# Will this change to a Trainium2 kernel pass its check?

The kernel runs 3 model parts in a row (dinov, qwen, clip) on the 8 cores of one Trainium2 chip. It is written with Tile and Bass and kept as a source tree under src/, which a build step joins into one file. The check builds it, runs it in the instruction-level simulator with the race detector on, and compares the outputs with a reference. The source before the change passes.

## The change

~~~diff
--- a/src/main.py
+++ b/src/main.py
@@ -8,7 +8,8 @@
 from src.dinov.kernel import run as run_dinov
 from src.dinov.plan import plan as plan_dinov
 from src.dinov.common import input_shard_spec as spec_dinov
-from src.qwen.kernel import tile_qwen25_bias_two_layers_t640_kernel as run_qwen
+from src.qwen.kernel import run as run_qwen
+from src.qwen.plan import plan as plan_qwen
 from src.qwen.kernel import input_shard_spec as spec_qwen
 from src.clip.main import tile_clip_text_quick_two_layers_t640_kernel as run_clip
 from src.clip.main import input_shard_spec as spec_clip
@@ -40,13 +41,13 @@
     return x
 def tile_stack_dinov_qwen_clip_kernel(tc, ins, outs):
     exchange = Exchange(tc)
-    for i, (name, run, spec, shape) in enumerate(LAYERS):
-        mine = {k[len(name) + 1 :]: v for k, v in ins.items() if k.startswith(name + "_")}
-        if i:
-            mine["x"] = hand_on(tc, name, outs[i - 1], shape, spec().get("x"))
-            run(tc, mine, [outs[i]])
-        else:
-            with contextlib.ExitStack() as stack:
-                arena = Arena(tc, stack, [consts.plan(), plan_dinov()])
-                run(tc, arena.layers[name], exchange, consts.Consts(tc.nc, arena.layers["shared"]), mine, outs[i])
+    mine = {name: {k[len(name) + 1 :]: v for k, v in ins.items() if k.startswith(name + "_")} for name, *_ in LAYERS}
+    with contextlib.ExitStack() as stack:
+        arena = Arena(tc, stack, [consts.plan(), plan_dinov(), plan_qwen()])
+        shared = consts.Consts(tc.nc, arena.layers["shared"])
+        run_dinov(tc, arena.layers["dinov"], exchange, shared, mine["dinov"], outs[0])
+        mine["qwen"]["x"] = hand_on(tc, "qwen", outs[0], LAYERS[1][3], None)
+        run_qwen(tc, arena.layers["qwen"], exchange, shared, mine["qwen"], outs[1])
+    mine["clip"]["x"] = hand_on(tc, "clip", outs[1], LAYERS[2][3], None)
+    run_clip(tc, mine["clip"], [outs[2]])
 
--- a/src/qwen/attn.py
+++ b/src/qwen/attn.py
@@ -1,6 +1,7 @@
 from types import SimpleNamespace
+from src.common.consts import EPS
 from src.qwen.common import (
-    ACTF, ALU, BF16, CHUNKS, CT, D, E, EPS, F32, HQ, KT, NEG, N_CORES, OT, P, PT, ROWS, RP, RT, SCALE, T,
+    ACTF, ALU, BF16, CHUNKS, CT, D, E, F32, HQ, KT, NEG, N_CORES, OT, P, PT, ROWS, RP, RT, SCALE, T,
 )
 from src.qwen.sched import Need
 from src.qwen.comm import gather_h2, kv_exchange, kv_slots
@@ -12,16 +13,16 @@
 HEAT_TURN, HEAT_MIX = 3, 2
 def rstd_by_table(cx, name, total, n):
     nc = cx.nc
-    r = cx.work.tile([total.shape[0], n], F32, name=name, tag="rstd", bufs=2)
+    r = cx.tile("rstd", [total.shape[0], n], F32, name)
     nc.scalar.activation(out=r[:], in_=total, func=ACTF.Ln, scale=1.0 / D, bias=cx.eps[:total.shape[0], 0:1])
     nc.scalar.activation(out=r[:], in_=r[:], func=ACTF.Exp, scale=-0.5)
     return r[:]
 def rstd_by_pow(cx, name, total):
     nc = cx.nc
-    r = cx.work.tile([OT, 2], F32, name=name, tag="rcol", bufs=2)
+    r = cx.tile("rcol", [OT, 2], F32, name)
     nc.vector.tensor_scalar(out=r[:, 0:1], in0=total, scalar1=1.0 / D, scalar2=EPS, op0=ALU.mult, op1=ALU.add)
     nc.gpsimd.tensor_tensor(out=r[:, 1:2], in0=r[:, 0:1], in1=cx.mhalf[:], op=ALU.pow)
-    dg = cx.work.tile([OT, OT], F32, name=name + "_d", tag="rdiag", bufs=2)
+    dg = cx.tile("rdiag", [OT, OT], F32, name + "_d")
     nc.vector.tensor_scalar_mul(dg[:], cx.ident32[:OT, :OT], r[:, 1:2])
     yield 0, 1500
     ps = cx.bank(name + "_b", F32, 1, 0)
@@ -31,8 +32,8 @@
 def first_norm(cx, ch):
     nc = cx.nc
     xin = cx.xin[ch]
-    sq = cx.wts.tile([PT, D], BF16, name=f"sq{ch}", tag=f"wd{2 + ch}")
-    r = cx.work.tile([PT, 4], F32, name=f"r0_{ch}", tag="r0", bufs=2)
+    sq = cx.tile(f"sq{ch}", [PT, D], BF16)
+    r = cx.tile("r0", [PT, 4], F32, f"r0_{ch}")
     nc.scalar.activation(out=sq[:], in_=xin[:], func=ACTF.Square, accum_out=r[:, 0:1])
     nc.scalar.activation(out=r[:, 1:2], in_=r[:, 0:1], func=ACTF.Ln, scale=1.0 / D, bias=cx.eps[:PT])
     nc.scalar.activation(out=r[:, 2:3], in_=r[:, 1:2], func=ACTF.Exp, scale=-0.5)
@@ -42,12 +43,12 @@
         mm = nc.tensor.transpose(xps[:, k * PT:(k + 1) * PT], xin[:, k:D:KT], cx.ident[:PT, :PT])
     passed(cx, ("x", 0, ch, 0), mm)
     view = xps[:, :KT * PT].rearrange("p (k t) -> p k t", t=PT)
-    h1 = cx.work.tile([P, KT, PT], BF16, name=f"h1_0_{ch}", tag="h1", bufs=2)
+    h1 = cx.tile("h1", [P, KT, PT], BF16, f"h1_0_{ch}")
     for ks in (slice(0, 6), slice(6, 12)):
         nc.vector.tensor_tensor(out=h1[:, ks], in0=view[:, ks], in1=cx.gpk[:, ks].unsqueeze(2).to_broadcast([P, 6, PT]), op=ALU.mult)
     yield 1000, 300
-    tables = cx.work.tile([P, 3, PT], F32, name=f"tab{ch}", tag="tab", bufs=2)
-    inv = cx.work.tile([P, PT], BF16, name=f"inv{ch}", tag="inv", bufs=2)
+    tables = cx.tile("tab", [P, 3, PT], F32, f"tab{ch}")
+    inv = cx.tile("inv", [P, PT], BF16, f"inv{ch}")
     def finish():
         ps = cx.bank(f"ps_r{ch}", F32, 0, 0)
         for i in (1, 0):
@@ -67,7 +68,7 @@
     yield 400, 0
 def rstd_of(cx, x, name, by_table):
     nc = cx.nc
-    sq = cx.work.tile([P, KT, OT], BF16, name=name + "_sq", tag="osend", bufs=2)
+    sq = cx.tile("osend", [P, KT, OT], BF16, name + "_sq")
     nc.scalar.activation(out=sq[:], in_=x[:], func=ACTF.Square)
     yield 0, 800
     ps = cx.bank(name + "_ps", F32, 0 if by_table else 1, 0)
@@ -84,7 +85,7 @@
 def scaled(cx, out, x, r, gain, ks):
     nc = cx.nc
     n = ks.stop - ks.start
-    t = cx.work.tile([P, KT, OT], F32, name="nrm", tag="nrm", bufs=1)
+    t = cx.tile("nrm", [P, KT, OT], F32)
     nc.vector.tensor_tensor(out=t[:, ks], in0=x[:, ks], in1=r.unsqueeze(1).to_broadcast([P, n, OT]), op=ALU.mult)
     nc.vector.tensor_tensor(out=out, in0=t[:, ks], in1=gain[:, ks].unsqueeze(2).to_broadcast([P, n, OT]), op=ALU.mult)
 def later_norm(cx, l, ch):
@@ -101,7 +102,7 @@
     half = E // 2
     shape = [half, heads, PT]
     cos, sin = tables[:, 0].unsqueeze(1), tables[:, 1].unsqueeze(1)
-    a, b = (cx.work.tile([P, heads, PT], F32, name=n, tag=f"{n}{heads}", bufs=1) for n in ("ropea", "ropeb"))
+    a, b = (cx.tile(f"{n}{heads}", [P, heads, PT], F32, n) for n in ("ropea", "ropeb"))
     nc.vector.tensor_tensor(out=b[:half], in0=src[half:], in1=sin[half:].to_broadcast(shape), op=ALU.mult)
     nc.vector.tensor_tensor(out=b[half:], in0=src[:half], in1=sin[:half].to_broadcast(shape), op=ALU.mult)
     nc.vector.tensor_tensor(out=a[:], in0=src, in1=cos.to_broadcast([P, heads, PT]), op=ALU.mult)
@@ -131,7 +132,7 @@
     cx.drv.post("kv", l, ch, wait=WAIT_KV if l else 5000)
 def queries(cx, l, ch):
     nc, w, h1 = cx.nc, cx.w[l], cx.h1[ch]
-    qT = cx.work.tile([P, HQ, PT], BF16, name=f"qT{l}_{ch}", tag="qT", bufs=2)
+    qT = cx.tile("qT", [P, HQ, PT], BF16, f"qT{l}_{ch}")
     cx.qT[ch] = qT[:].rearrange("p h t -> p (h t)")
     for part in range(2):
         ps = cx.bank(f"ps_q{l}_{ch}_{part}", F32, l, ch)
@@ -156,24 +157,24 @@
         self.keys = self.n * CT
         self.blocks = [(at, min(P, self.keys - at)) for at in range(0, self.keys, P)]
         self.full = sum(size == P for at, size in self.blocks)
-        self.pT = cx.work.tile([P, T // P, ROWS], BF16, name=f"pT{l}_{ch}", tag="pT", bufs=1)
+        self.pT = cx.tile("pT", [P, T // P, ROWS], BF16, f"pT{l}_{ch}")
         self.p, self.top, self.max_of, self.s = {}, {}, {}, None
     def score(self, r):
         cx, nc, l, ch, n = self.cx, self.cx.nc, self.l, self.ch, self.n
         if n > 1 or r % 2 == 0:
-            self.s = cx.score.tile([P, CHUNKS, 512], F32, name=f"ps_s{l}_{ch}_{r}", tag="s")
+            self.s = cx.psum("s", [P, CHUNKS, 512], F32, f"ps_s{l}_{ch}_{r}")
         s = self.s if n > 1 else self.s[:, r % 2:r % 2 + 1]
         for c in range(n):
             mm = nc.tensor.matmul(s[:RP, c, :CT], cx.qT[ch][:, r * RP:(r + 1) * RP], cx.kT[:, c * CT:(c + 1) * CT], start=True, stop=True)
         passed(cx, ("s", l, ch, r), mm)
         mask = cx.mask[:, 0:r + 2:r + 1, :] if n > 1 else cx.mask[:, 1 + r:2 + r, :]
-        sm = cx.work.tile([RP, CHUNKS, CT], F32, name=f"sm{l}_{ch}_{r}", tag="sm", bufs=2)
-        self.top[r] = top = cx.work.tile([RP, 4], F32, name=f"top{l}_{ch}_{r}", tag="top", bufs=4)
+        sm = cx.tile("sm", [RP, CHUNKS, CT], F32, f"sm{l}_{ch}_{r}")
+        self.top[r] = top = cx.tile("top", [RP, 4], F32, f"top{l}_{ch}_{r}")
         if n == 1 and r % 2:
             cx.tc.declare_no_dep(mm.ins, self.max_of[r - 1].ins.name, reason="the two score tiles are on banks of their own")
         self.max_of[r] = nc.vector.tensor_tensor_reduce(out=sm[:, :n], in0=s[:RP, :n, :CT], in1=mask, scale=-SCALE, scalar=-2 * NEG,
                                        op0=ALU.add, op1=ALU.min, accum_out=top[:, 0:1])
-        self.p[r] = p = cx.work.tile([RP, T], BF16, name=f"p{l}_{ch}_{r}", tag="p", bufs=2)
+        self.p[r] = p = cx.tile("p", [RP, T], BF16, f"p{l}_{ch}_{r}")
         nc.scalar.activation(out=p[:, :self.keys], in_=sm[:, :n].rearrange("p c t -> p (c t)"), func=ACTF.Exp,
                              bias=top[:, 0:1], scale=-1.0, accum_out=top[:, 1:2])
     def normalize(self, r):
@@ -224,14 +225,14 @@
     ps = cx.bank(f"ps_mix{l}_{ch}", F32, l, ch)
     for b, (at, size) in enumerate(blocks):
         nc.tensor.matmul(ps[:, :ROWS], cx.v[:size, b, :], sx.pT[:size, b, :], start=b == 0, stop=b == len(blocks) - 1)
-    mix = cx.work.tile([P, HQ, PT], BF16, name=f"mix{l}_{ch}", tag="mix", bufs=2)
+    mix = cx.tile("mix", [P, HQ, PT], BF16, f"mix{l}_{ch}")
     nc.scalar.copy(mix[:].rearrange("p h t -> p (h t)"), ps[:, :ROWS])
     cx.mix[ch] = mix
     heat(cx, HEAT_MIX)
     yield 246 * len(blocks), 700
 def project(cx, l, ch):
     nc, w, mix = cx.nc, cx.w[l], cx.mix[ch]
-    send = cx.work.tile([P, KT, OT], BF16, name=f"osend{l}_{ch}", tag="osend", bufs=2)
+    send = cx.tile("osend", [P, KT, OT], BF16, f"osend{l}_{ch}")
     recv = cx.orecv[ch]
     x = cx.x[ch]
     for i in range(2):
@@ -251,7 +252,7 @@
 def ffn_input(cx, l, ch, by_table=False):
     r = yield from rstd_of(cx, cx.x[ch], f"n2_{l}_{ch}", by_table)
     n = cx.split[ch]
-    h2 = cx.work.tile([P, n, KT // n, OT], BF16, name=f"h2_{l}_{ch}", tag="h2", bufs=2)
+    h2 = cx.tile("h2", [P, n, KT // n, OT], BF16, f"h2_{l}_{ch}")
     every = cx.h2in[ch]
     for i in range(n):
         scaled(cx, h2[:, i], cx.x[ch], r, g_m(cx, l), slice(i * KT // n, (i + 1) * KT // n))
@@ -259,11 +260,11 @@
     cx.h2[ch] = lambda k: every[:, k * n // KT, :, k % (KT // n), :]
 def landing(cx, l, ch, pair):
     n = cx.split[ch] = 3 if l == ch == 0 else 1
-    cx.orecv[ch] = cx.work.tile([P, KT, OT], BF16, name=f"orecv{l}_{ch}", tag="orecv", bufs=2)
-    cx.h2in[ch] = cx.big.tile([P, n, N_CORES, KT // n, OT], BF16, name=f"h2all{l}_{ch}", tag="h2all", bufs=2)
+    cx.orecv[ch] = cx.tile("orecv", [P, KT, OT], BF16, f"orecv{l}_{ch}")
+    cx.h2in[ch] = cx.tile("h2all", [P, n, N_CORES, KT // n, OT], BF16, f"h2all{l}_{ch}")
     outs = [*kv_slots(cx, ch), cx.orecv[ch][:], *(cx.h2in[ch][:, i] for i in range(n))]
     if pair:
-        cx.h1in[ch] = cx.work.tile([P, 2, KT, OT], BF16, name=f"h1_{l}_{ch}", tag="h1", bufs=2)
+        cx.h1in[ch] = cx.tile("h1", [P, 2, KT, OT], BF16, f"h1_{l}_{ch}")
         outs.append(cx.h1in[ch][:, 1])
     return outs, 2 + n + pair
 def chain(cx, l, ch):
--- a/src/qwen/common.py
+++ b/src/qwen/common.py
@@ -17,7 +17,6 @@
 F = 8960 // N_CORES
 FT = 9
 SCALE = 0.088388348
-EPS = 1e-6
 NEG = -1.0e37
 def fw(m):
     return min(P, F - m * P)
--- a/src/qwen/ffn.py
+++ b/src/qwen/ffn.py
@@ -12,7 +12,7 @@
     return lambda k: t[:, k, at:at + fw(m)]
 def gate_up(cx, l, ch):
     nc, w, h2 = cx.nc, cx.w[l], cx.h2[ch]
-    hid = cx.big.tile([P, FT, CT], BF16, name=f"hid{l}_{ch}", tag="hid", bufs=1)
+    hid = cx.tile("hid", [P, FT, CT], BF16, f"hid{l}_{ch}")
     parts = range(KT // QUANTUM)
     both = ("gate", "up")
     order = [(m, which, part) for m in range(FT) for which in both for part in parts]
@@ -22,14 +22,14 @@
     for m, which, part in order:
         n, cols = fw(m), tile_cols(w, which, m)
         if part == 0:
-            banks[m, which] = cx.ffn.tile([P, 512], F32, name=f"ps_{which}{l}_{ch}_{m}", tag="f")
+            banks[m, which] = cx.psum("f", [P, 512], F32, f"ps_{which}{l}_{ch}_{m}")
         ps = banks[m, which][:n, :CT]
         for k in range(part * QUANTUM, (part + 1) * QUANTUM):
             mm = nc.tensor.matmul(ps, cols(k), h2(k), start=k == 0, stop=k == KT - 1)
             if k == 0 and which == "gate":
                 passed(cx, ("g", l, ch, m), mm)
         if part == parts[-1] and which == "gate":
-            th = ths[m] = cx.work.tile([P, CT], F32, name="th", tag="th", bufs=2)
+            th = ths[m] = cx.tile("th", [P, CT], F32)
             nc.scalar.activation(out=th[:n], in_=ps, func=ACTF.Tanh, scale=0.5)
             nc.vector.tensor_scalar(out=th[:n], in0=th[:n], scalar1=0.5, scalar2=0.5, op0=ALU.mult, op1=ALU.add)
             nc.vector.tensor_tensor(out=th[:n], in0=th[:n], in1=ps, op=ALU.mult)
@@ -43,13 +43,13 @@
     yin = cx.yin[ch]
     take = add_piece if l + 1 < LAYERS else finish_piece
     for i, (lo, hi) in enumerate(PIECES):
-        send = cx.big.tile([P, N_CORES, hi - lo, OT], BF16, name=f"ysend{l}_{ch}_{lo}", tag="ysend", bufs=2)
+        send = cx.tile("ysend", [P, N_CORES, hi - lo, OT], BF16, f"ysend{l}_{ch}_{lo}")
         for m in range(lo, hi):
             if solo:
                 solo_down_tile(cx, l, ch, m, send, m - lo)
                 yield FT * 164, 0
                 continue
-            ps = cx.ffn.tile([P, 512], F32, name=f"ps_y{l}_{ch}_{m}", tag="f")
+            ps = cx.psum("f", [P, 512], F32, f"ps_y{l}_{ch}_{m}")
             for k in range(FT):
                 n = last if k == FT - 1 else P
                 mm = nc.tensor.matmul(ps[:, :CT], w.down[m // 3][:n, k, (m % 3) * P:(m % 3 + 1) * P], hid[:n, k, :],
@@ -63,7 +63,7 @@
         scatter_y(cx, yin[i], send[:])
         cx.drv.spawn(take(cx, l, ch, i, yin[i]), rank=0, wait=FIRST_WAIT if l == ch == 0 and hi == KT else 5200)
 def y_landing(cx, l, ch):
-    whole = cx.big.tile([P, N_CORES * KT * OT], BF16, name=f"yrecv{l}_{ch}", tag="yrecv", bufs=1)
+    whole = cx.tile("yrecv", [P, N_CORES * KT * OT], BF16, f"yrecv{l}_{ch}")
     cx.yin[ch] = []
     for lo, hi in PIECES:
         part = whole[:, N_CORES * lo * OT:N_CORES * hi * OT]
@@ -74,7 +74,7 @@
     lo, hi = PIECES[i]
     n = (hi - lo) * OT
     flat = recv.rearrange("p r m t -> p r (m t)")
-    s = cx.work.tile([P, 4, n], F32, name="ysum", tag="ysum", bufs=1)
+    s = cx.tile("ysum", [P, 4, n], F32)
     nc.vector.tensor_tensor(out=s[:], in0=flat[:, 0:4], in1=flat[:, 4:8], op=ALU.add)
     nc.vector.tensor_tensor(out=s[:, 0:2], in0=s[:, 0:2], in1=s[:, 2:4], op=ALU.add)
     nc.vector.tensor_tensor(out=s[:, 0], in0=s[:, 0], in1=s[:, 1], op=ALU.add)
@@ -85,17 +85,16 @@
     if PIECES[i][1] == KT:
         cx.drv.post("y", l, ch, wait=3200)
     yield 0, 0
-OUT_PARTS = ("wo0", "wo1", "wq00", "wq01")
 OUT_GROUPS = (((0, 1, 2, 3),), ((0,), (1,), (2, 3)))
 def out_landing(cx):
-    tiles = [cx.wts.tile([P, N_CORES, (hi - lo) * P], BF16, name=f"every{lo}", tag=tag) for tag, (lo, hi) in zip(OUT_PARTS, PIECES)]
+    tiles = [cx.tile(f"every{lo}", [P, N_CORES, (hi - lo) * P], BF16) for lo, hi in PIECES]
     cx.every = [[t[at:at + OT] for t in tiles] for at in (0, 64)]
     return [t[:, 1:] for half in cx.every for t in half], sum(len(g) for g in OUT_GROUPS)
 def finish_piece(cx, l, ch, i, recv):
     nc = cx.nc
     lo, hi = PIECES[i]
     group = next(g for g in OUT_GROUPS[ch] if i in g)
-    xb = cx.work.tile([P, hi - lo, OT], BF16, name=f"xb{ch}_{i}", tag="xb", bufs=4)
+    xb = cx.tile("xb", [P, hi - lo, OT], BF16, f"xb{ch}_{i}")
     sum_piece(cx, ch, i, recv, out=xb[:].rearrange("p m t -> p (m t)"))
     yield 0, 0 if ch and hi == KT else 2000
     yield Need("out link")
@@ -115,7 +114,7 @@
             if core.rank == 0:
                 for j in group:
                     cols = slice(PIECES[j][0] * P, PIECES[j][1] * P)
-                    out = cx.outs[0][ch * CT:(ch + 1) * CT, cols].rearrange("(r t) d -> t r d", t=OT)
+                    out = cx.out[ch * CT:(ch + 1) * CT, cols].rearrange("(r t) d -> t r d", t=OT)
                     nc.sync.dma_start(out=out, in_=cx.every[ch][j])
     if hi == KT:
         cx.drv.post("out", ch, wait=4000)
--- a/src/qwen/kernel.py
+++ b/src/qwen/kernel.py
@@ -1,10 +1,8 @@
 from types import SimpleNamespace
-import concourse.bass as bass
 from concourse import mybir
-from src.qwen.common import CHUNKS, ENG, F32, LAYERS, P
+from src.qwen.common import CHUNKS, ENG, F32, LAYERS, OT, P, PT
 from src.qwen.sched import Driver, Need
-from src.common.exchange import Exchange
-from src.qwen.setup import alloc, consts, identity, load_params, load_positions, load_rope, load_x, params, rope_tables
+from src.qwen.setup import alloc, zero_fills, load_params, load_positions, load_rope, load_x, params, rope_tables
 from src.qwen.prefetch import load_kv, plan
 from src.qwen.attn import chain, landing
 from src.qwen.ffn import down, gate_up, out_landing, y_landing
@@ -53,12 +51,12 @@
 def heat(cx, n, cols=512):
     if not cx.early or not n:
         return
-    junk = cx.ffn.tile([P, 512], F32, name=f"junk{cx.nc.next_id()}", tag="f")
+    junk = cx.psum("f", [P, 512], F32, f"junk{cx.nc.next_id()}")
     for _ in range(n):
         cx.nc.tensor.matmul(junk[:, :cols], cx.ones[:], cx.ones[:, 0:1].to_broadcast([P, cols]), start=True, stop=True)
 def bank(cx, name, dt, l, ch):
-    pool, tag = (cx.ffn, "f") if cx.early and l == ch == 0 else (cx.att, "m")
-    return pool.tile([P, 2048 // mybir.dt.size(dt)], dt, name=name, tag=tag)
+    slot = "f" if cx.early and l == ch == 0 else "m"
+    return cx.psum(slot, [P, 2048 // mybir.dt.size(dt)], dt, name)
 def after_setup(cx):
     rope_tables(cx)
     yield 200, 0
@@ -70,11 +68,13 @@
     yield Need(*event)
     yield from gen
 ARRIVALS = {("wkv", 0): 6000, ("wkv", 1): 12300, ("wq", 0): 11300, ("wq", 1): 13800, ("wq", 2): 16000, ("wq", 3): 18500}
-def context(tc, ins, outs):
-    cx = SimpleNamespace(tc=tc, nc=tc.nc, ins=ins, outs=outs)
+def context(tc, tiles, exchange, consts, ins, out):
+    cx = SimpleNamespace(tc=tc, nc=tc.nc, ins=ins, out=out, tile=tiles.tile, psum=tiles.bank)
+    cx.ident, cx.ones, cx.ones32, cx.eps = consts.ident, consts.ones, consts.ones_f, consts.eps
+    cx.ident32, cx.mhalf = consts.ident_f[0:PT, 0:PT], consts.minus_half[0:OT]
     cx.early = True
     cx.drv = Driver(idle=lambda now, until: warm(cx, now, until))
-    cx.exchange = Exchange(tc)
+    cx.exchange = exchange
     cx.plan, cx.loads, cx.lanes = plan(), [], []
     cx.sets = []
     cx.w = [SimpleNamespace(q={}, gate=[], up=[], down=[]) for _ in range(LAYERS)]
@@ -82,28 +82,18 @@
         setattr(cx, name, {})
     cx.bank = lambda *args: bank(cx, *args)
     return cx
-def tile_qwen25_bias_two_layers_t640_kernel(tc, ins, outs):
+def run(tc, tiles, exchange, consts, ins, out):
     nc = tc.nc
-    cx = context(tc, ins, outs)
-    with (
-        tc.tile_pool(name="keep", bufs=1) as cx.keep,
-        tc.tile_pool(name="wts", bufs=1) as cx.wts,
-        tc.tile_pool(name="work", bufs=1) as cx.work,
-        tc.tile_pool(name="big", bufs=1) as cx.big,
-        tc.tile_pool(name="ffn", bufs=4, space=bass.MemoryType.PSUM) as cx.ffn,
-        tc.psum_pool(name="score", bufs=1) as cx.score,
-        tc.psum_pool(name="att", bufs=2) as cx.att,
-        tc.manual_schedule(engines={ENG.PE, ENG.Activation, ENG.DVE, ENG.Pool}),
-    ):
+    cx = context(tc, tiles, exchange, consts, ins, out)
+    with tc.manual_schedule(engines={ENG.PE, ENG.Activation, ENG.DVE, ENG.Pool}):
         alloc(cx)
         load_x(cx, 0)
         load_kv(cx, 0)
         load_rope(cx)
         nc.scalar.preload_act_table_set("natural_log_exp_and_others")
-        identity(cx)
         load_params(cx)
         load_positions(cx)
-        consts(cx)
+        zero_fills(cx)
         relink(cx, *(landing(cx, 0, ch, pair=False) for ch in range(CHUNKS)))
         cx.drv.expect(ARRIVALS)
         cx.drv.spawn(after_setup(cx), rank=0, wait=6400)
--- /dev/null
+++ b/src/qwen/plan.py
@@ -0,0 +1,33 @@
+from src.common.arena import Plan
+def plan():
+    p = Plan("qwen")
+    at = p.row(
+        "kept", "down:passes", mask=3200, kT=1280, vT=1280, v=1280, prm=192, gpk=32, rope=640, pos=64, prows=256
+    )
+    at = p.row(at, "down:last", x0=1920, x1=1920)
+    p.row(
+        at, "chains:passes", rstd=(160, 2), r0=(32, 2), inv=(160, 2), top=(32, 4), rcol=(32, 2), rdiag=(160, 2),
+        ropea1=320, ropeb1=320,
+    )
+    at = p.row("early", "chains:last", xb=(320, 4))
+    p.row(at, "chains:passes", sm=(2560, 2), pT=4800, ropea3=960)
+    at = p.row("queue", "down:passes", wk=3072, wv=3072, wq10=4608, wq11=4608)
+    p.row(at, "last:start", every8=4096)
+    p.row(at + 4608, "last:start", every10=4096)
+    at = p.row(at, "down:passes", wq00=4608, wq01=4608)
+    p.row(at, "down:last", wgate0=6144, wup0=6144)
+    at = p.row("late", "chains:last", hid=5760, h2all=(7680, 2), yrecv=7680, ysend=(2560, 2), ysum=2560)
+    p.row(at, "chains:passes", h2=(960, 2))
+    at = p.row("wide", "chains:passes", h1=(1920, 2), tab=(960, 2), qT=(960, 2), nrm=1920)
+    p.row(at, "last:start", every0=8192)
+    p.row(at + 9216, "last:start", every4=8192)
+    at = p.row(at, "down:passes", wo0=9216, wo1=9216)
+    for i, slots in enumerate((dict(xin0=3072), dict(xin1=3072), dict(sq0=3072, cs=1024), dict(sq1=3072, brow=2048))):
+        p.row(at + 6912 * i, "down:chains", **slots)
+    at = p.row(at, "passes:last", wd0=6912, wd1=6912, wd2=6912, wd3=6912)
+    p.row(at, "chains:last", wgate1=6144, wup1=6144, wgate4=2304, wup4=2304)
+    at = p.row("right", "chains:last", wgate2=6144, wup2=6144, wgate3=6144, wup3=6144, th=(1280, 2))
+    p.row(at, "chains:passes", orecv=(960, 2), ropeb3=960, p=(1280, 2), mix=(960, 2), osend=(960, 2))
+    p.banks(0, "chains:last", f=(1, 4), s=2, m=(1, 2))
+    return p
+
--- a/src/qwen/prefetch.py
+++ b/src/qwen/prefetch.py
@@ -23,14 +23,14 @@
     cx.loads.append(section)
 def load_kv(cx, l, anchor=None):
     w = cx.w[l]
-    w.kv = [cx.wts.tile([P, KT, E], BF16, name=f"w{i}{l}", tag=f"w{i}") for i in "kv"]
+    w.kv = [cx.tile(f"w{i}", [P, KT, E], BF16, f"w{i}{l}") for i in "kv"]
     for i, t in zip("kv", w.kv):
         load(cx, t, [(t[:], by_row(cx, f"w_{i}", l))], anchor, window=4 if l else None)
 def load_q(cx, l, parts, anchor=None):
     w = cx.w[l]
     for part in parts:
         for half in range(2):
-            t = cx.wts.tile([P, KT // 2, 3 * E], BF16, name=f"wq{l}_{part}{half}", tag=f"wq{part}{half}")
+            t = cx.tile(f"wq{part}{half}", [P, KT // 2, 3 * E], BF16, f"wq{l}_{part}{half}")
             src = by_row(cx, "w_q", l)[:, half * 6:half * 6 + 6, part * 3 * E:(part + 1) * 3 * E]
             load(cx, t, [(t[:, k:k + 3], src[:, k:k + 3]) for k in (0, 3)], anchor, window=4 if l else None)
             w.q[part, half] = t
@@ -38,7 +38,7 @@
     w = cx.w[l]
     w.o = []
     for i in range(2):
-        t = cx.wts.tile([P, HQ, D // 2], BF16, name=f"wo{l}_{i}", tag=f"wo{i}")
+        t = cx.tile(f"wo{i}", [P, HQ, D // 2], BF16, f"wo{l}_{i}")
         src = by_row(cx, "w_o", l)[:, :, i * D // 2:(i + 1) * D // 2]
         load(cx, t, [(t[:, h:h + 2], src[:, h:h + 2]) for h in range(0, HQ, 2)], anchor, window=4 if l else None)
         w.o.append(t)
@@ -46,7 +46,7 @@
     w = cx.w[l]
     cols = slice(2 * i * P, min(F, (2 * i + 2) * P))
     for name in ("gate", "up"):
-        t = cx.wts.tile([P, KT, cols.stop - cols.start], BF16, name=f"w{name}{l}_{i}", tag=f"w{name}{i}")
+        t = cx.tile(f"w{name}{i}", [P, KT, cols.stop - cols.start], BF16, f"w{name}{l}_{i}")
         src = by_row(cx, f"w_{name}", l)[:, :, cols]
         load(cx, t, [(t[:, k:k + 6], src[:, k:k + 6]) for k in (0, 6)], anchor, window=None if l == i == 0 else 4)
         getattr(w, name).append(t)
@@ -54,7 +54,7 @@
     w, src = cx.w[l], cx.ins["w_down"][l]
     full = (FT - 1) * P
     cols = slice(i * 3 * P, (i + 1) * 3 * P)
-    t = cx.wts.tile([P, FT, 3 * P], BF16, name=f"wd{l}_{i}", tag=f"wd{i}")
+    t = cx.tile(f"wd{i}", [P, FT, 3 * P], BF16, f"wd{l}_{i}")
     rows = src[:full, cols].rearrange("(k p) n -> p k n", p=P)
     load(cx, t, [(t[:, k:k + 4, :], rows[:, k:k + 4]) for k in (0, 4)] + [(t[:F - full, FT - 1, :], src[full:, cols])], anchor)
     w.down.append(t)
--- a/src/qwen/setup.py
+++ b/src/qwen/setup.py
@@ -1,8 +1,7 @@
 import numpy as np
-from concourse.masks import make_identity
 from src.common.topology import arms
 from src.qwen.common import (
-    ALU, BF16, CHUNKS, CT, D, E, ENG, EPS, F32, HQ, KT, LAYERS, NEG, N_CORES, OT, P, PT, RP, RT, SYNC, T,
+    ALU, BF16, CHUNKS, CT, D, E, ENG, F32, HQ, KT, LAYERS, NEG, N_CORES, OT, P, PT, RP, RT, SYNC, T,
 )
 def position_table():
     table = np.zeros((N_CORES, RP, RT + N_CORES), np.float32)
@@ -15,29 +14,22 @@
             table[c, :, RT + b] = OT * (c ^ b)
     return table
 def alloc(cx):
-    pool = cx.keep
-    cx.ident = pool.tile([P, P], BF16, name="ident")
-    cx.ones = pool.tile([P, P], BF16, name="ones")
-    cx.ident32 = pool.tile([PT, PT], F32, name="ident32")
-    cx.ones32 = pool.tile([PT, P], F32, name="ones32")
-    cx.mhalf = pool.tile([OT, 1], F32, name="mhalf")
-    cx.eps = pool.tile([P, 1], F32, name="eps")
-    cx.prm = pool.tile([P, 2 * LAYERS * KT], F32, name="prm")
-    cx.gpk = pool.tile([P, KT], BF16, name="gpk")
-    cx.brow = cx.big.tile([P, (HQ + 2) * E], BF16, name="brow", tag="hid", bufs=1)
-    cx.rope = pool.tile([P, CHUNKS, 2, PT], BF16, name="rope")
-    cx.mask = pool.tile([RP, 1 + RT, CT], BF16, name="mask")
-    cx.kT = pool.tile([P, T], BF16, name="kT")
-    cx.vT = pool.tile([P, T], BF16, name="vT")
-    cx.v = pool.tile([P, T // P, E], BF16, name="v")
-    cx.cs = pool.tile([PT, CHUNKS, 4, E // 2], BF16, name="cs")
-    cx.pos = pool.tile([RP, RT + N_CORES], F32, name="pos")
-    cx.rows = pool.tile([P, P], BF16, name="prows")
-    cx.x = [pool.tile([P, KT, OT], F32, name=f"x{ch}") for ch in range(CHUNKS)]
+    cx.prm = cx.tile("prm", [P, 2 * LAYERS * KT], F32)
+    cx.gpk = cx.tile("gpk", [P, KT], BF16)
+    cx.brow = cx.tile("brow", [P, (HQ + 2) * E], BF16)
+    cx.rope = cx.tile("rope", [P, CHUNKS, 2, PT], BF16)
+    cx.mask = cx.tile("mask", [RP, 1 + RT, CT], BF16)
+    cx.kT = cx.tile("kT", [P, T], BF16)
+    cx.vT = cx.tile("vT", [P, T], BF16)
+    cx.v = cx.tile("v", [P, T // P, E], BF16)
+    cx.cs = cx.tile("cs", [PT, CHUNKS, 4, E // 2], BF16)
+    cx.pos = cx.tile("pos", [RP, RT + N_CORES], F32)
+    cx.rows = cx.tile("prows", [P, P], BF16)
+    cx.x = [cx.tile(f"x{ch}", [P, KT, OT], F32) for ch in range(CHUNKS)]
 def load_x(cx, ch, anchor=None):
     nc, tc = cx.nc, cx.tc
     rows = cx.ins["x"].rearrange("(h t) d -> t h d", h=CHUNKS)
-    cx.xin[ch] = cx.wts.tile([PT, D], BF16, name=f"xin{ch}", tag=f"wd{ch}")
+    cx.xin[ch] = cx.tile(f"xin{ch}", [PT, D], BF16)
     for core in arms(tc, ENG.SP):
         for here, there in sides(core):
             inst = nc.sync.dma_start(out=cx.xin[ch][here, :], in_=rows[there, ch, :])
@@ -76,20 +68,12 @@
     return cx.prm[:, l * KT:(l + 1) * KT]
 def g_m(cx, l):
     return cx.prm[:, (LAYERS + l) * KT:(LAYERS + l + 1) * KT]
-def identity(cx):
+def zero_fills(cx):
     nc = cx.nc
-    make_identity(nc, cx.ident[:])
     nc.vector.memset(cx.brow[:], 0.0)
-    nc.vector.memset(cx.ones[:], 1.0)
     nc.vector.memset(cx.rows[64:, :], 0.0)
-def consts(cx):
-    nc = cx.nc
-    nc.vector.memset(cx.eps[:], EPS)
-    nc.vector.memset(cx.ones32[:], 1.0)
-    nc.vector.memset(cx.mhalf[:], -0.5)
     nc.vector.memset(cx.mask[:, 0, :], 0.0)
     nc.vector.memset(cx.v[:], 0.0)
-    nc.vector.tensor_copy(cx.ident32[:], cx.ident[:PT, :PT])
 def params(cx):
     nc = cx.nc
     ps = cx.bank("ps_prm", BF16, 0, 1)
@@ -110,7 +94,7 @@
     nc.vector.tensor_scalar_mul(cx.rope[half:, :, 1], view[half:, :, 1], -1.0)
 def masks(cx):
     nc = cx.nc
-    both = cx.work.tile([RP, 2, N_CORES, OT], F32, name="steps", tag="sm", bufs=2)
+    both = cx.tile("sm", [RP, 2, N_CORES, OT], F32, "steps")
     step, keys = both[:, 0], both[:, 1]
     nc.gpsimd.iota(step, pattern=[[0, N_CORES], [1, OT]], base=0, channel_multiplier=0, allow_small_or_imprecise_dtypes=True)
     nc.vector.tensor_tensor(out=keys, in0=step, in1=cx.pos[:, RT:].unsqueeze(2).to_broadcast([RP, N_CORES, OT]), op=ALU.add)
--- a/src/qwen/solo.py
+++ b/src/qwen/solo.py
@@ -9,11 +9,11 @@
 def solo_gate_up(cx, l, ch):
     nc, w = cx.nc, cx.w[l]
     h2, gathered = cx.h2[ch], cx.h2in[ch]
-    hid = cx.hid[ch] = cx.big.tile([P, FT, CT], BF16, name=f"hid{l}_{ch}", tag="hid", bufs=1)
+    hid = cx.hid[ch] = cx.tile("hid", [P, FT, CT], BF16, f"hid{l}_{ch}")
     for m in range(FT):
         n = fw(m)
-        th = cx.work.tile([P, CT], F32, name="th", tag="th", bufs=2)
-        banks = [cx.ffn.tile([P, 512], F32, name=f"ps_{which}{l}_{ch}_{m}", tag="f") for which in ("gate", "up")]
+        th = cx.tile("th", [P, CT], F32)
+        banks = [cx.psum("f", [P, 512], F32, f"ps_{which}{l}_{ch}_{m}") for which in ("gate", "up")]
         gate, up = (bank[:n, :CT] for bank in banks)
         summed, bent, out = semaphores(cx)
         reads = [w.gate[m // 2], w.up[m // 2], gathered]
@@ -38,7 +38,7 @@
     last = F - (FT - 1) * P
     cols = slice(m % 3 * P, (m % 3 + 1) * P)
     summed, _, out = semaphores(cx)
-    ps = cx.ffn.tile([P, 512], F32, name=f"ps_y{l}_{ch}_{m}", tag="f")
+    ps = cx.psum("f", [P, 512], F32, f"ps_y{l}_{ch}_{m}")
     with cx.tc.tile_critical(name=f"down{l}_{ch}_{m}", done={(summed, 1): [hid, w], (out, 1): [ps, send]}):
         for k in range(FT):
             n = last if k == FT - 1 else P
~~~

## Review

The diff moves the qwen tiles, apart from the constants it now shares, from tile pools into a plan built with the class Plan of src/common/arena.py. How does that file place a row, compare the phases of two slots, order a slot's reuse, and lay out the banks?

~~~text
$ cat -n src/common/arena.py | sed -n '1,80p'
1	import math
2	from concourse import mybir
3	from src.common.names import P
4	STAGES = (
5	    "ln1", "attend", "oproj", "gates", "down",
6	    "chains", "passes", "last",
7	    "start", "rest",
8	)
9	BANK_BYTES = 2048
10	SIZES = {
11	    "shared": 1600,
12	    "kept": 12544,
13	    "small": 1376,
14	    "early": 12288,
15	    "queue": 36864,
16	    "late": 38656,
17	    "wide": 72640,
18	    "right": 36864,
19	}
20	AREAS, END = {}, 0
21	for _name, _size in SIZES.items():
22	    AREAS[_name] = END
23	    END += _size
24	class Slot:
25	    def __init__(self, start, size, bufs, life):
26	        first, _, last = life.partition(":")
27	        self.start, self.size, self.bufs, self.end = start, size, bufs, start + size * bufs
28	        self.first, self.last = STAGES.index(first), STAGES.index(last or first)
29	    def meets(self, other):
30	        bytes_meet = self.start < other.end and other.start < self.end
31	        return bytes_meet and self.first <= other.last and other.first <= self.last
32	class Plan:
33	    def __init__(self, layer):
34	        self.layer, self.sbuf, self.psum = layer, {}, {}
35	    def row(self, at, life, **slots):
36	        return self._row(self.sbuf, AREAS.get(at, at), life, slots)
37	    def banks(self, at, life, **slots):
38	        return self._row(self.psum, at, life, slots)
39	    def _row(self, space, at, life, slots):
40	        for name, size in slots.items():
41	            assert name not in space, f"{self.layer}: slot {name} is planned twice"
42	            size, bufs = size if isinstance(size, tuple) else (size, 1)
43	            space[name] = Slot(at, size, bufs, life)
44	            at = space[name].end
45	        return at
46	def check(plans, space, end):
47	    slots = [(f"{p.layer}.{name}", s) for p in plans for name, s in getattr(p, space).items()]
48	    for i, (name, s) in enumerate(slots):
49	        assert s.end <= end, f"{space}: {name} ends at {s.end}, behind {end}"
50	        for other, o in slots[:i]:
51	            assert not s.meets(o), f"{space}: {name} ({s.start}-{s.end}) and {other} ({o.start}-{o.end}) meet"
52	class Tiles:
53	    def __init__(self, arena, plan):
54	        self.arena, self.plan = arena, plan
55	    def _tile(self, pool, space, unit, slot, shape, dtype, name):
56	        s = space[slot]
57	        size = math.prod(shape[1:]) * mybir.dt.size(dtype)
58	        assert shape[0] <= P and size <= s.size * unit, f"{self.plan.layer}.{slot}: {shape} needs {size} bytes"
59	        tag = f"{self.plan.layer}_{slot}"
60	        return pool.tile(shape, dtype, name=name or tag, tag=tag, bufs=s.bufs, offset=s.start * unit)
61	    def tile(self, slot, shape, dtype, name=None):
62	        return self._tile(self.arena.sbuf, self.plan.sbuf, 1, slot, shape, dtype, name)
63	    def bank(self, slot, shape, dtype, name=None):
64	        return self._tile(self.arena.psum, self.plan.psum, BANK_BYTES, slot, shape, dtype, name)
65	class Arena:
66	    def __init__(self, tc, stack, plans):
67	        check(plans, "sbuf", END)
68	        check(plans, "psum", 8)
69	        self.sbuf = stack.enter_context(tc.sbuf_pool(name="sbuf", bufs=1, reuse_waits="tile"))
70	        self.psum = stack.enter_context(tc.psum_pool(name="psum", bufs=1, reuse_waits="tile"))
71	        self.layers = {p.layer: Tiles(self, p) for p in plans}
~~~

Rows place slots from an area's start or a given byte; check refuses two slots that meet both in bytes and in stages, and both pools are opened with reuse_waits set to tile. The diff moves the memsets of brow and rows from identity, ahead of load_params, to zero_fills after it. Which tiles and partitions does load_params write?

~~~text
$ cat -n src/qwen/setup.py | sed -n '28,107p'
28	    cx.rope = pool.tile([P, CHUNKS, 2, PT], BF16, name="rope")
29	    cx.mask = pool.tile([RP, 1 + RT, CT], BF16, name="mask")
30	    cx.kT = pool.tile([P, T], BF16, name="kT")
31	    cx.vT = pool.tile([P, T], BF16, name="vT")
32	    cx.v = pool.tile([P, T // P, E], BF16, name="v")
33	    cx.cs = pool.tile([PT, CHUNKS, 4, E // 2], BF16, name="cs")
34	    cx.pos = pool.tile([RP, RT + N_CORES], F32, name="pos")
35	    cx.rows = pool.tile([P, P], BF16, name="prows")
36	    cx.x = [pool.tile([P, KT, OT], F32, name=f"x{ch}") for ch in range(CHUNKS)]
37	def load_x(cx, ch, anchor=None):
38	    nc, tc = cx.nc, cx.tc
39	    rows = cx.ins["x"].rearrange("(h t) d -> t h d", h=CHUNKS)
40	    cx.xin[ch] = cx.wts.tile([PT, D], BF16, name=f"xin{ch}", tag=f"wd{ch}")
41	    for core in arms(tc, ENG.SP):
42	        for here, there in sides(core):
43	            inst = nc.sync.dma_start(out=cx.xin[ch][here, :], in_=rows[there, ch, :])
44	            if anchor is not None:
45	                tc.add_manual_dep(inst.ins, anchor.ins.name, SYNC, reason="behind the first chunk's loads")
46	def sides(core):
47	    c = core.rank
48	    return [(slice(i * OT, (i + 1) * OT), slice(who * OT, (who + 1) * OT)) for i, who in enumerate((c, c ^ 1))]
49	def load_rope(cx):
50	    nc, tc = cx.nc, cx.tc
51	    nc.scalar.dma_start(out=cx.gpk[:], in_=cx.ins["g_a"][0].rearrange("(p k) -> p k", k=KT))
52	    cos, sin = (cx.ins[name].rearrange("(h t) d -> t h d", h=CHUNKS) for name in ("cos", "sin"))
53	    for core in arms(tc, ENG.Activation):
54	        for here, there in sides(core):
55	            nc.scalar.dma_start(out=cx.cs[here, :, 0, :], in_=cos[there, :, :])
56	            nc.scalar.dma_start(out=cx.cs[here, :, 2, :], in_=sin[there, :, :])
57	def load_positions(cx):
58	    nc, tc = cx.nc, cx.tc
59	    pos = nc.inline_tensor(position_table(), name="positions")
60	    for core in arms(tc, ENG.Pool):
61	        nc.gpsimd.dma_start(out=cx.pos[:], in_=pos[core.rank])
62	B_Q = 2 * LAYERS * KT
63	B_K = B_Q + LAYERS * HQ
64	B_V = B_K + LAYERS
65	def load_params(cx):
66	    nc = cx.nc
67	    at = 0
68	    for name in ("b_k", "b_v", "b_q"):
69	        row = cx.ins[name][0:1, :]
70	        nc.gpsimd.dma_start(out=cx.brow[0:1, at:at + row.shape[1]], in_=row)
71	        at += row.shape[1]
72	    for name, at in (("b_k", B_K), ("b_v", B_V), ("b_q", B_Q), ("g_m", LAYERS * KT), ("g_a", 0)):
73	        src = cx.ins[name].rearrange("l (k p) -> (l k) p", p=P)
74	        nc.gpsimd.dma_start(out=cx.rows[at:at + src.shape[0], :], in_=src)
75	def g_a(cx, l):
76	    return cx.prm[:, l * KT:(l + 1) * KT]
77	def g_m(cx, l):
78	    return cx.prm[:, (LAYERS + l) * KT:(LAYERS + l + 1) * KT]
79	def identity(cx):
80	    nc = cx.nc
81	    make_identity(nc, cx.ident[:])
82	    nc.vector.memset(cx.brow[:], 0.0)
83	    nc.vector.memset(cx.ones[:], 1.0)
84	    nc.vector.memset(cx.rows[64:, :], 0.0)
85	def consts(cx):
86	    nc = cx.nc
87	    nc.vector.memset(cx.eps[:], EPS)
88	    nc.vector.memset(cx.ones32[:], 1.0)
89	    nc.vector.memset(cx.mhalf[:], -0.5)
90	    nc.vector.memset(cx.mask[:, 0, :], 0.0)
91	    nc.vector.memset(cx.v[:], 0.0)
92	    nc.vector.tensor_copy(cx.ident32[:], cx.ident[:PT, :PT])
93	def params(cx):
94	    nc = cx.nc
95	    ps = cx.bank("ps_prm", BF16, 0, 1)
96	    nc.tensor.transpose(ps[:, :B_Q], cx.rows[:B_Q, :], cx.ident[:B_Q, :B_Q])
97	    nc.vector.tensor_copy(cx.prm[:], ps[:, :B_Q])
98	def rope_tables(cx):
99	    nc = cx.nc
100	    half = E // 2
101	    both = cx.cs[:].rearrange("p c (i j) e -> p c i j e", i=2)
102	    nc.vector.tensor_copy(both[:, :, :, 1], both[:, :, :, 0])
103	    ps = cx.bank("ps_rope", BF16, 0, 1)
104	    view = ps[:, :2 * CHUNKS * PT].rearrange("p (c i t) -> p c i t", c=CHUNKS, i=2)
105	    for ch in range(CHUNKS):
106	        for i in range(2):
107	            nc.tensor.transpose(view[:, ch, i], cx.cs[:, ch, 2 * i:2 * i + 2, :].rearrange("p a e -> p (a e)"), cx.ident[:PT, :PT])
~~~

load_params writes brow only in partition 0 by gpsimd DMA and rows from partition 0 to B_V plus LAYERS; the diff's zero_fills then clears all of brow, rows from 64, mask row 0 and v. Who reads brow, rows and the shared constants, and with which partitions?

~~~text
$ grep -rnE 'brow|cx\.rows|\.ones32|cx\.ones\b|mhalf|ident32|ones_f|minus_half|ident_f|EPS\b|def hand_on|class Consts|b_[qkv]\b' src
src/qwen/common.py:20:EPS = 1e-6
src/qwen/setup.py:5:    ALU, BF16, CHUNKS, CT, D, E, ENG, EPS, F32, HQ, KT, LAYERS, NEG, N_CORES, OT, P, PT, RP, RT, SYNC, T,
src/qwen/setup.py:20:    cx.ones = pool.tile([P, P], BF16, name="ones")
src/qwen/setup.py:21:    cx.ident32 = pool.tile([PT, PT], F32, name="ident32")
src/qwen/setup.py:22:    cx.ones32 = pool.tile([PT, P], F32, name="ones32")
src/qwen/setup.py:23:    cx.mhalf = pool.tile([OT, 1], F32, name="mhalf")
src/qwen/setup.py:27:    cx.brow = cx.big.tile([P, (HQ + 2) * E], BF16, name="brow", tag="hid", bufs=1)
src/qwen/setup.py:35:    cx.rows = pool.tile([P, P], BF16, name="prows")
src/qwen/setup.py:68:    for name in ("b_k", "b_v", "b_q"):
src/qwen/setup.py:70:        nc.gpsimd.dma_start(out=cx.brow[0:1, at:at + row.shape[1]], in_=row)
src/qwen/setup.py:72:    for name, at in (("b_k", B_K), ("b_v", B_V), ("b_q", B_Q), ("g_m", LAYERS * KT), ("g_a", 0)):
src/qwen/setup.py:74:        nc.gpsimd.dma_start(out=cx.rows[at:at + src.shape[0], :], in_=src)
src/qwen/setup.py:82:    nc.vector.memset(cx.brow[:], 0.0)
src/qwen/setup.py:83:    nc.vector.memset(cx.ones[:], 1.0)
src/qwen/setup.py:84:    nc.vector.memset(cx.rows[64:, :], 0.0)
src/qwen/setup.py:87:    nc.vector.memset(cx.eps[:], EPS)
src/qwen/setup.py:88:    nc.vector.memset(cx.ones32[:], 1.0)
src/qwen/setup.py:89:    nc.vector.memset(cx.mhalf[:], -0.5)
src/qwen/setup.py:92:    nc.vector.tensor_copy(cx.ident32[:], cx.ident[:PT, :PT])
src/qwen/setup.py:96:    nc.tensor.transpose(ps[:, :B_Q], cx.rows[:B_Q, :], cx.ident[:B_Q, :B_Q])
src/qwen/attn.py:3:    ACTF, ALU, BF16, CHUNKS, CT, D, E, EPS, F32, HQ, KT, NEG, N_CORES, OT, P, PT, ROWS, RP, RT, SCALE, T,
src/qwen/attn.py:22:    nc.vector.tensor_scalar(out=r[:, 0:1], in0=total, scalar1=1.0 / D, scalar2=EPS, op0=ALU.mult, op1=ALU.add)
src/qwen/attn.py:23:    nc.gpsimd.tensor_tensor(out=r[:, 1:2], in0=r[:, 0:1], in1=cx.mhalf[:], op=ALU.pow)
src/qwen/attn.py:25:    nc.vector.tensor_scalar_mul(dg[:], cx.ident32[:OT, :OT], r[:, 1:2])
src/qwen/attn.py:28:    nc.tensor.matmul(ps[:, :OT], cx.ones32[:OT], dg[:], start=True, stop=True)
src/qwen/attn.py:54:            nc.tensor.matmul(ps[:, i * PT:(i + 1) * PT], r[:, 2 + i:3 + i].to_broadcast([PT, P]), cx.ident32[:], start=True, stop=True)
src/qwen/attn.py:59:    bias = {name: (cx.brow[:, i * E:(i + 1) * E], inv[:]) for i, name in enumerate(order)}
src/qwen/attn.py:76:            nc.tensor.matmul(ps[:, :OT], cx.ones[:], sq[:, k, :], start=k == 0, stop=k == KT - 1)
src/qwen/attn.py:81:        nc.tensor.matmul(ps[:OT, 0:1], sq[:, k, :], cx.ones[:, 0:1], start=k == 0, stop=k == KT - 1)
src/qwen/attn.py:96:    whole = lambda i: (cx.rows[:], cx.ident[:, i:i + 1].to_broadcast([P, PT]))
src/qwen/kernel.py:18:        "b_q": (None, "hbm"),
src/qwen/kernel.py:19:        "b_k": (None, "hbm"),
src/qwen/kernel.py:20:        "b_v": (None, "hbm"),
src/qwen/kernel.py:58:        cx.nc.tensor.matmul(junk[:, :cols], cx.ones[:], cx.ones[:, 0:1].to_broadcast([P, cols]), start=True, stop=True)
src/main.py:23:def hand_on(tc, name, y, shape, spec):
src/common/consts.py:3:EPS = 1e-6
src/common/consts.py:6:    p.row("shared", "ln1:rest", ident=256, ident_f=512, ones=256, ones_f=512, eps=32, minus_half=32)
src/common/consts.py:8:class Consts:
src/common/consts.py:12:        self.ident_f, self.ones_f = (tiles.tile(n, [P, P], F32) for n in ("ident_f", "ones_f"))
src/common/consts.py:13:        self.eps, self.minus_half = (tiles.tile(n, [P, 1], F32) for n in ("eps", "minus_half"))
(66 lines in all)
~~~

From the diff, the biases b_k, b_v and b_q of layer 0 reach brow through load_params, and zero_fills now follows. Does the reference draw these biases as nonzero values?

~~~text
$ grep -rnE 'b_q|b_k|b_v|tol|bias|normal|zeros' reference.py
11:    return (shift + scale * jax.random.normal(key, shape, jnp.float32)).astype(jnp.bfloat16)
19:    return {'dinov_x': _draw(ks[0], (1152, 1536), 1.0, 0.0), 'dinov_g_a': _draw(ks[1], (1536,), 0.1, 1.0), 'dinov_b_a': _draw(ks[2], (1536,), 0.1, 0.0), 'dinov_w_q': _draw(ks[3], (1536, 1536), 0.03317, 0.0), 'dinov_b_q': _draw(ks[4], (1536,), 0.1, 0.0), 'dinov_w_k': _draw(ks[5], (1536, 1536), 0.03317, 0.0), 'dinov_b
21:def _ln(v, gain, bias, eps):
23:    return c * jax.lax.rsqrt(jnp.mean(c * c, axis=-1, keepdims=True) + eps) * gain + bias
33:def _dinov(x, g_a, b_a, w_q, b_q, w_k, b_k, w_v, b_v, w_o, b_o, ls_a, g_m, b_m, w_gate, b_gate, w_up, b_up, w_down, b_down, ls_m):
34:    x, g_a, b_a, w_q, b_q, w_k, b_k, w_v, b_v, w_o, b_o, ls_a, g_m, b_m, w_gate, b_gate, w_up, b_up, w_down, b_down, ls_m = (a.astype(jnp.float32) for a in (x, g_a, b_a, w_q, b_q, w_k, b_k, w_v, b_v, w_o, b_o, ls_a, g_m, b_m, w_gate, b_gate, w_up, b_up, w_down, b_down, ls_m))
36:    q = (h @ w_q + b_q).reshape(1152, 24, 1, 64)
37:    k = (h @ w_k + b_k).reshape(1152, 24, 64)
38:    val = (h @ w_v + b_v).reshape(1152, 24, 64)
51:def _qwen(x, g_a, w_q, b_q, w_k, b_k, w_v, b_v, w_o, g_m, w_gate, w_up, w_down, cos, sin):
52:    x, g_a, w_q, b_q, w_k, b_k, w_v, b_v, w_o, g_m, w_gate, w_up, w_down, cos, sin = (a.astype(jnp.float32) for a in (x, g_a, w_q, b_q, w_k, b_k, w_v, b_v, w_o, g_m, w_gate, w_up, w_down, cos, sin))
55:        q = (h @ w_q[i] + b_q[i]).reshape(640, 2, 6, 128)
56:        k = (h @ w_k[i] + b_k[i]).reshape(640, 2, 128)
57:        val = (h @ w_v[i] + b_v[i]).reshape(640, 2, 128)
72:def _clip(x, g_a, b_a, w_q, b_q, w_k, b_k, w_v, b_v, w_o, b_o, g_m, b_m, w_up, b_up, w_down, b_down):
73:    x, g_a, b_a, w_q, b_q, w_k, b_k, w_v, b_v, w_o, b_o, g_m, b_m, w_up, b_up, w_down, b_down = (a.astype(jnp.float32) for a in (x, g_a, b_a, w_q, b_q, w_k, b_k, w_v, b_v, w_o, b_o, g_m, b_m, w_up, b_up, w_down, b_down))
76:        q = (h @ w_q[i] + b_q[i]).reshape(640, 20, 1, 64)
77:        k = (h @ w_k[i] + b_k[i]).reshape(640, 20, 64)
78:        val = (h @ w_v[i] + b_v[i]).reshape(640, 20, 64)
92:def reference(dinov_x, dinov_g_a, dinov_b_a, dinov_w_q, dinov_b_q, dinov_w_k, dinov_b_k, dinov_w_v, dinov_b_v, dinov_w_o, dinov_b_o, dinov_ls_a, dinov_g_m, dinov_b_m, dinov_w_gate, dinov_b_gate, dinov_w_up, dinov_b_up, dinov_w_down, dinov_b_down, dinov_ls_m, qwen_g_a, qwen_w_q, qwen_b_q, qwen_w_k, qwen_b_k, qwen_w_v
93:    y0 = _dinov(dinov_x, dinov_g_a, dinov_b_a, dinov_w_q, dinov_b_q, dinov_w_k, dinov_b_k, dinov_w_v, dinov_b_v, dinov_w_o, dinov_b_o, dinov_ls_a, dinov_g_m, dinov_b_m, dinov_w_gate, dinov_b_gate, dinov_w_up, dinov_b_up, dinov_w_down, dinov_b_down, dinov_ls_m)
94:    y1 = _qwen(y0[:640, :1536], qwen_g_a, qwen_w_q, qwen_b_q, qwen_w_k, qwen_b_k, qwen_w_v, qwen_b_v, qwen_w_o, qwen_g_m, qwen_w_gate, qwen_w_up, qwen_w_down, qwen_cos, qwen_sin)
95:    y2 = _clip(y1[:640, :1280], clip_g_a, clip_b_a, clip_w_q, clip_b_q, clip_w_k, clip_b_k, clip_w_v, clip_b_v, clip_w_o, clip_b_o, clip_g_m, clip_b_m, clip_w_up, clip_b_up, clip_w_down, clip_b_down)
~~~

Brow is read at attn.py line 59 as the layer 0 bias operand, rows whole at line 96; qwen adds b_q, b_k, b_v per layer. The truncated line 19 of the reference did not show the qwen bias scale. What standard deviation does that line give qwen_b_q, qwen_b_k and qwen_b_v?

~~~text
$ cat -n reference.py | sed -n '8,70p'
8	kernel_name = 'stack_dinov_qwen_clip'
9	
10	def _draw(key, shape, scale, shift):
11	    return (shift + scale * jax.random.normal(key, shape, jnp.float32)).astype(jnp.bfloat16)
12	
13	def _angles(first, count, width, base):
14	    steps = base ** (-jnp.arange(0, width, 2, dtype=jnp.float32) / width)
15	    return jnp.arange(first, first + count, dtype=jnp.float32)[:, None] * steps[None, :]
16	
17	def setup_inputs():
18	    ks = jax.random.split(jax.random.key(0), 54)
19	    return {'dinov_x': _draw(ks[0], (1152, 1536), 1.0, 0.0), 'dinov_g_a': _draw(ks[1], (1536,), 0.1, 1.0), 'dinov_b_a': _draw(ks[2], (1536,), 0.1, 0.0), 'dinov_w_q': _draw(ks[3], (1536, 1536), 0.03317, 0.0), 'dinov_b_q': _draw(ks[4], (1536,), 0.1, 0.0), 'dinov_w_k': _draw(ks[5], (1536, 1536), 0.03317, 0.0), 'dinov_b_k': _draw(ks[6], (1536,), 0.1, 0.0), 'dinov_w_v': _draw(ks[7], (1536, 1536), 0.025516, 0.0), 'dinov_b_v': _draw(ks[8], (1536,), 0.1, 0.0), 'dinov_w_o': _draw(ks[9], (1536, 1536), 0.051031, 0.0), 'dinov_b_o': _draw(ks[10], (1536,), 0.1, 0.0), 'dinov_ls_a': _draw(ks[11], (1536,), 0.1, 0.8), 'dinov_g_m': _draw(ks[12], (1536,), 0.1, 1.0), 'dinov_b_m': _draw(ks[13], (1536,), 0.1, 0.0), 'dinov_w_gate': _draw(ks[14], (1536, 4096), 0.025516, 0.0), 'dinov_b_gate': _draw(ks[15], (4096,), 0.1, 0.0), 'dinov_w_up': _draw(ks[16], (1536, 4096), 0.025516, 0.0), 'dinov_b_up': _draw(ks[17],
20	
21	def _ln(v, gain, bias, eps):
22	    c = v - jnp.mean(v, axis=-1, keepdims=True)
23	    return c * jax.lax.rsqrt(jnp.mean(c * c, axis=-1, keepdims=True) + eps) * gain + bias
24	
25	def _rms(v, gain, eps):
26	    return v * jax.lax.rsqrt(jnp.mean(v * v, axis=-1, keepdims=True) + eps) * gain
27	
28	def _turn_qwen(v, cos, sin):
29	    n = cos.shape[-1]
30	    lo, hi, rest = (v[..., :n].copy(), v[..., n:2 * n].copy(), v[..., 2 * n:].copy())
31	    return jnp.concatenate([lo * cos - hi * sin, hi * cos + lo * sin, rest], axis=-1)
32	
33	def _dinov(x, g_a, b_a, w_q, b_q, w_k, b_k, w_v, b_v, w_o, b_o, ls_a, g_m, b_m, w_gate, b_gate, w_up, b_up, w_down, b_down, ls_m):
34	    x, g_a, b_a, w_q, b_q, w_k, b_k, w_v, b_v, w_o, b_o, ls_a, g_m, b_m, w_gate, b_gate, w_up, b_up, w_down, b_down, ls_m = (a.astype(jnp.float32) for a in (x, g_a, b_a, w_q, b_q, w_k, b_k, w_v, b_v, w_o, b_o, ls_a, g_m, b_m, w_gate, b_gate, w_up, b_up, w_down, b_down, ls_m))
35	    h = _ln(x, g_a, b_a, 1e-06)
36	    q = (h @ w_q + b_q).reshape(1152, 24, 1, 64)
37	    k = (h @ w_k + b_k).reshape(1152, 24, 64)
38	    val = (h @ w_v + b_v).reshape(1152, 24, 64)
39	    s = jnp.einsum('tkge,rke->kgtr', q, k) * 0.125
40	    mix = jnp.einsum('kgtr,rke->tkge', jax.nn.softmax(s, axis=-1), val).reshape(1152, 1536)
41	    y = mix @ w_o + b_o
42	    y = y * ls_a
43	    x = x + y
44	    h = _ln(x, g_m, b_m, 1e-06)
45	    hid = jax.nn.silu(h @ w_gate + b_gate) * (h @ w_up + b_up)
46	    y = hid @ w_down + b_down
47	    y = y * ls_m
48	    x = x + y
49	    return x.astype(jnp.bfloat16)
50	
51	def _qwen(x, g_a, w_q, b_q, w_k, b_k, w_v, b_v, w_o, g_m, w_gate, w_up, w_down, cos, sin):
52	    x, g_a, w_q, b_q, w_k, b_k, w_v, b_v, w_o, g_m, w_gate, w_up, w_down, cos, sin = (a.astype(jnp.float32) for a in (x, g_a, w_q, b_q, w_k, b_k, w_v, b_v, w_o, g_m, w_gate, w_up, w_down, cos, sin))
53	    for i in range(2):
54	        h = _rms(x, g_a[i], 1e-06)
55	        q = (h @ w_q[i] + b_q[i]).reshape(640, 2, 6, 128)
56	        k = (h @ w_k[i] + b_k[i]).reshape(640, 2, 128)
57	        val = (h @ w_v[i] + b_v[i]).reshape(640, 2, 128)
58	        q = _turn_qwen(q, cos[:, None, None, :], sin[:, None, None, :])
59	        k = _turn_qwen(k, cos[:, None, :], sin[:, None, :])
60	        s = jnp.einsum('tkge,rke->kgtr', q, k) * 0.088388348
61	        gap = jnp.arange(640)[:, None] - jnp.arange(640)[None, :]
62	        s = jnp.where(gap >= 0, s, -jnp.inf)
63	        mix = jnp.einsum('kgtr,rke->tkge', jax.nn.softmax(s, axis=-1), val).reshape(640, 1536)
64	        y = mix @ w_o[i]
65	        x = x + y
66	        h = _rms(x, g_m[i], 1e-06)
67	        hid = jax.nn.silu(h @ w_gate[i]) * (h @ w_up[i])
68	        y = hid @ w_down[i]
69	        x = x + y
70	    return x.astype(jnp.bfloat16)
~~~

The diff's hunks of kernel.py place zero_fills behind load_params and load_positions and hand one shared Exchange in. In which order do the emission steps stand after that, and which engines keep program order?

~~~text
$ cat -n src/qwen/kernel.py | sed -n '28,107p'
28	def main(cx):
29	    drv = cx.drv
30	    steps = [(l, ch) for l in range(LAYERS) for ch in range(CHUNKS)]
31	    for i, (l, ch) in enumerate(steps):
32	        yield Need("h2", l, ch)
33	        if i == 0:
34	            cx.early = False
35	            cx.nc.scalar.preload_act_table_set("exp_and_others")
36	        cx.exchange.settle()
37	        solo = i + 1 == len(steps)
38	        yield from (solo_gate_up if solo else gate_up)(cx, l, ch)
39	        if i == 0:
40	            yield Need("sent", 0, 1)
41	            relink(cx, y_landing(cx, l, ch))
42	        yield from down(cx, l, ch, solo)
43	        if l + 1 < LAYERS:
44	            yield Need("h2", *steps[i + 1])
45	            relink(cx, landing(cx, l + 1, ch, pair=True), y_landing(cx, *steps[i + 1]))
46	            drv.spawn(after(("y", l, ch), chain(cx, l + 1, ch)), rank=1)
47	        elif ch == 0:
48	            yield Need("h2", *steps[i + 1])
49	            relink(cx, y_landing(cx, *steps[i + 1]), out_landing(cx))
50	            drv.post("out link")
51	def warm(cx, now, until):
52	    heat(cx, int((until - now) * 0.85 / 213), 256)
53	def heat(cx, n, cols=512):
54	    if not cx.early or not n:
55	        return
56	    junk = cx.ffn.tile([P, 512], F32, name=f"junk{cx.nc.next_id()}", tag="f")
57	    for _ in range(n):
58	        cx.nc.tensor.matmul(junk[:, :cols], cx.ones[:], cx.ones[:, 0:1].to_broadcast([P, cols]), start=True, stop=True)
59	def bank(cx, name, dt, l, ch):
60	    pool, tag = (cx.ffn, "f") if cx.early and l == ch == 0 else (cx.att, "m")
61	    return pool.tile([P, 2048 // mybir.dt.size(dt)], dt, name=name, tag=tag)
62	def after_setup(cx):
63	    rope_tables(cx)
64	    yield 200, 0
65	    cx.drv.post("rope")
66	    yield 0, 4000
67	    params(cx)
68	    yield 100, 0
69	def after(event, gen):
70	    yield Need(*event)
71	    yield from gen
72	ARRIVALS = {("wkv", 0): 6000, ("wkv", 1): 12300, ("wq", 0): 11300, ("wq", 1): 13800, ("wq", 2): 16000, ("wq", 3): 18500}
73	def context(tc, ins, outs):
74	    cx = SimpleNamespace(tc=tc, nc=tc.nc, ins=ins, outs=outs)
75	    cx.early = True
76	    cx.drv = Driver(idle=lambda now, until: warm(cx, now, until))
77	    cx.exchange = Exchange(tc)
78	    cx.plan, cx.loads, cx.lanes = plan(), [], []
79	    cx.sets = []
80	    cx.w = [SimpleNamespace(q={}, gate=[], up=[], down=[]) for _ in range(LAYERS)]
81	    for name in ("xin", "h1", "qT", "mix", "h2", "hid", "h1in", "h2in", "orecv", "yin", "split"):
82	        setattr(cx, name, {})
83	    cx.bank = lambda *args: bank(cx, *args)
84	    return cx
85	def tile_qwen25_bias_two_layers_t640_kernel(tc, ins, outs):
86	    nc = tc.nc
87	    cx = context(tc, ins, outs)
88	    with (
89	        tc.tile_pool(name="keep", bufs=1) as cx.keep,
90	        tc.tile_pool(name="wts", bufs=1) as cx.wts,
91	        tc.tile_pool(name="work", bufs=1) as cx.work,
92	        tc.tile_pool(name="big", bufs=1) as cx.big,
93	        tc.tile_pool(name="ffn", bufs=4, space=bass.MemoryType.PSUM) as cx.ffn,
94	        tc.psum_pool(name="score", bufs=1) as cx.score,
95	        tc.psum_pool(name="att", bufs=2) as cx.att,
96	        tc.manual_schedule(engines={ENG.PE, ENG.Activation, ENG.DVE, ENG.Pool}),
97	    ):
98	        alloc(cx)
99	        load_x(cx, 0)
100	        load_kv(cx, 0)
101	        load_rope(cx)
102	        nc.scalar.preload_act_table_set("natural_log_exp_and_others")
103	        identity(cx)
104	        load_params(cx)
105	        load_positions(cx)
106	        consts(cx)
107	        relink(cx, *(landing(cx, 0, ch, pair=False) for ch in range(CHUNKS)))
~~~

Line 19 is cut before the qwen biases, so the bias scale stays unshown. The kernel order is load_params, load_positions, then zero_fills, all outside the driver. The diff also shares one Exchange between dinov and qwen: whose counts, relinks and settles does src/common/exchange.py keep across the two layers?

~~~text
$ cat -n src/common/exchange.py | sed -n '1,80p'
1	import concourse.bass as bass
2	from src.common.names import CORES, ENG
3	from src.common.topology import arms, arrivals, by_die, count
4	GROUPS = [list(range(CORES))]
5	class Exchange:
6	    def __init__(self, tc):
7	        self.tc, self.block, self.cc = tc, None, None
8	        self.unsettled = []
9	        self.owed = {}
10	        self.reading = []
11	    def open(self, landing, sems=0, kinds=(), reads=0):
12	        self.close()
13	        landing = [t if isinstance(t, bass.AP) else t[:] for t in landing]
14	        self.block = self.tc.collective(
15	            replica_groups=GROUPS, shared_outs=landing, sems=sems + len(kinds) + reads, alternate_barrier_sems=True
16	        )
17	        self.cc = self.block.__enter__()
18	        slots = list(self.cc.sems)
19	        self.free, self.kinds = slots[:sems], dict(zip(kinds, slots[sems:]))
20	        self.read_sems = slots[sems + len(kinds) :]
21	    def close(self):
22	        self.settle()
23	        self.settle_reads(0)
24	        if self.block:
25	            self.block.__exit__(None, None, None)
26	            self.block = None
27	    def _arrival(self, kind):
28	        return self.kinds[kind] if kind in self.kinds else self.take()
29	    def take(self):
30	        return self.free.pop(0)
31	    def broadcast(self, dst, src, later=False, **pattern):
32	        sem = self._arrival(None)
33	        gain = self.cc.remote_dma_broadcast_einops(dst, src, remote_sem=sem, **pattern)
34	        self.unsettled.append((self.cc, sem, gain, dst))
35	        if not later:
36	            self.settle()
37	    def settle(self):
38	        for cc, sem, gain, dst in self.unsettled:
39	            cc.wait_inc(sem, gain, acquire=[dst])
40	        self.unsettled.clear()
41	    def post(self, moves, landing, kind=None, sem=None, wait=True, then=None, sources=(), narrow=False):
42	        plan = [by_die(rank, moves(rank), narrow) for rank in range(CORES)]
43	        gains, sem, read = arrivals(plan), sem or self._arrival(kind), self._read_slot()
44	        alike = len(set(gains)) == 1 and not then
45	        for core in arms(self.tc, ENG.Pool, *([ENG.SP] if then else [])):
46	            if plan[core.rank]:
47	                self.cc.remote_dma_fused(self._transfers(core, plan[core.rank], sem), local_sem=read)
48	            else:
49	                self.cc.wait_entry_barrier(synchronizes=[])
50	            if wait and not alike:
51	                self._wait_here(core, sem, gains, landing, then)
52	        if read:
53	            (gain,) = {sum(count(engines) for engines, _ in sets) for sets in plan}
54	            self.reading.append((kind, read, gain, list(sources)))
55	        if wait and alike:
56	            self.cc.wait_inc(sem, gains[0], acquire=landing)
57	        if not wait:
58	            owed, there = self.owed.setdefault(sem, ([0] * CORES, []))
59	            owed[:] = [a + b for a, b in zip(owed, gains)]
60	            there += landing
61	    def arrive(self, sem):
62	        gains, landing = self.owed.pop(sem)
63	        for core in arms(self.tc, ENG.Pool):
64	            self._wait_here(core, sem, gains, landing, None)
65	    def _wait_here(self, core, sem, gains, landing, then):
66	        if gains[core.rank]:
67	            self.cc.wait_inc(sem, gains[core.rank], acquire=landing)
68	            if then:
69	                then()
70	    def _transfers(self, core, sets, sem):
71	        return [
72	            bass.RemoteDMATransfer(
73	                dma_engine_mask=engines,
74	                pieces=[([src], [core.dst(ap, r, sem, engines) for r, ap in dsts.items()]) for src, dsts in pieces],
75	            )
76	            for engines, pieces in sets
77	        ]
78	    def swap(self, *copies):
79	        src_of = lambda src, rank: src(rank) if callable(src) else src
80	        self.post(
~~~

The arena's pools carry reuse_waits set to tile, and wd0 now lies on the bytes of xin0 under another tag, as does qwen on dinov. Where do the libraries define reuse_waits and manual_schedule?

~~~text
$ grep -rnE 'reuse_waits|manual_schedule' lib/concourse
(library or docs, not printed)
~~~

The arena asserts that no two slots meet in bytes and stages, and the diff adds rows of qwen with stages from down to start. Which slots and banks does dinov plan, and until which stages do they live in the areas that qwen uses?

~~~text
$ grep -rnE 'p\.row|p\.banks|Plan\(|dict\(|[a-z0-9_]+=\(?[0-9]+' src/dinov/plan.py
3:    p = Plan("dinov")
4:    at = p.row("kept", "ln1:gates", x2=6912, gotA=2304, gotB=2304)
5:    p.row(at, "ln1:attend", zeros=1024)
6:    p.row(
7:        "small", "ln1:down", bias_qkv=32, ga=64, ba=32, head_rows=32, safe=32, scale=32, top=32, judge_tmp=128,
8:        any_unsafe=32, vec_rows=256, ffn_rows=256, vec=384, bo_ls=64,
10:    p.row("early", "ln1:down", w0=12288)
11:    p.row("queue", "ln1:gates", w1=12288, w2=12288, w3=12288)
12:    p.row("right", "ln1:oproj", woA=24576, woB=12288)
13:    p.row("right", "gates:down", w8=12288, w9=12288, w10=12288)
14:    at = p.row(
15:        "late", "ln1:attend", h=27648, w_qkv=13824, q01=2304, k01=2304, qk2=2304, kq2=2304, v=3584, mix=3456,
16:        mixA=2304, mixB=2304, inv=96, own_x=6144, ls_row=3072, mix_exact=3456,
18:    p.row(
19:        at, "ln1", xt0=3072, xt1=3072, xt2=3072, xt3=3072, xt4=3072, ln1_row=6144, bias_row=1152,
20:        sq_q01=2304, sq_k01=2304, sq_qk2=2304, stats=(96, 2), mv=(32, 2), rstd=(32, 2), xn=(3072, 2),
22:    at = p.row(at, "attend", exp0=2048, exp1=2048, exp2=2048, exp3=2048, exp4=2048, exp5=2048)
23:    p.row(
24:        at, "attend", x_q=6912, x_k=6912, x_joined=3072, x_top=32, x_shift=32, x_prob=2304, x_total=32,
25:        x_probT=2304, x_inv=32, x_unsafe=32,
27:    p.row(
28:        "late", "oproj:down", hid=9216, hid_got=9216, x2h=6912, rows0=1024, rows1=1024, rows2=1024, rows3=1024,
29:        rows4=512, rows5=512, every0=4096, every1=2048, every2=2048,
31:    p.row(
32:        "wide", "oproj:gates", h2all=6912, w4=12288, w5=12288, w6=12288, w7=12288, xb=1728, c=3456,
33:        rstd2=288, act=(1152, 3),
35:    p.row("wide", "down", y=(288, 3))
36:    p.banks(0, "ln1", turned0=1, turned1=1, pq01=(1, 2), pk01=(1, 2), pqk2=(1, 2))
37:    p.banks(0, "attend", score0=2, score1=2, acc=3, side=1)
38:    p.banks(0, "oproj:gates", b0=1, b1=1, b2=1, b3=1, b4=1, b5=1, b6=1, b7=1)
39:    p.banks(0, "down", down=(1, 5), turned=(1, 2))
~~~

Dinov's slots in kept, queue and wide that qwen overlaps from stage down end by gates, except y in wide at its start, while its down slots meet qwen rows from chains. Which operand does brow at attn.py line 59 supply, and for which layer?

~~~text
$ cat -n src/qwen/attn.py | sed -n '31,110p'
31	def first_norm(cx, ch):
32	    nc = cx.nc
33	    xin = cx.xin[ch]
34	    sq = cx.wts.tile([PT, D], BF16, name=f"sq{ch}", tag=f"wd{2 + ch}")
35	    r = cx.work.tile([PT, 4], F32, name=f"r0_{ch}", tag="r0", bufs=2)
36	    nc.scalar.activation(out=sq[:], in_=xin[:], func=ACTF.Square, accum_out=r[:, 0:1])
37	    nc.scalar.activation(out=r[:, 1:2], in_=r[:, 0:1], func=ACTF.Ln, scale=1.0 / D, bias=cx.eps[:PT])
38	    nc.scalar.activation(out=r[:, 2:3], in_=r[:, 1:2], func=ACTF.Exp, scale=-0.5)
39	    nc.scalar.activation(out=r[:, 3:4], in_=r[:, 1:2], func=ACTF.Exp, scale=0.5)
40	    xps = cx.bank(f"ps_x{ch}", BF16, 0, 0)
41	    for k in range(KT):
42	        mm = nc.tensor.transpose(xps[:, k * PT:(k + 1) * PT], xin[:, k:D:KT], cx.ident[:PT, :PT])
43	    passed(cx, ("x", 0, ch, 0), mm)
44	    view = xps[:, :KT * PT].rearrange("p (k t) -> p k t", t=PT)
45	    h1 = cx.work.tile([P, KT, PT], BF16, name=f"h1_0_{ch}", tag="h1", bufs=2)
46	    for ks in (slice(0, 6), slice(6, 12)):
47	        nc.vector.tensor_tensor(out=h1[:, ks], in0=view[:, ks], in1=cx.gpk[:, ks].unsqueeze(2).to_broadcast([P, 6, PT]), op=ALU.mult)
48	    yield 1000, 300
49	    tables = cx.work.tile([P, 3, PT], F32, name=f"tab{ch}", tag="tab", bufs=2)
50	    inv = cx.work.tile([P, PT], BF16, name=f"inv{ch}", tag="inv", bufs=2)
51	    def finish():
52	        ps = cx.bank(f"ps_r{ch}", F32, 0, 0)
53	        for i in (1, 0):
54	            nc.tensor.matmul(ps[:, i * PT:(i + 1) * PT], r[:, 2 + i:3 + i].to_broadcast([PT, P]), cx.ident32[:], start=True, stop=True)
55	        nc.scalar.copy(inv[:], ps[:, PT:2 * PT])
56	        nc.scalar.copy(tables[:, 2], ps[:, :PT])
57	        nc.vector.tensor_tensor(out=tables[:, :2], in0=cx.rope[:, ch], in1=ps[:, :PT].unsqueeze(1).to_broadcast([P, 2, PT]), op=ALU.mult)
58	    order = ["k", "v"] + [f"q{h}" for h in range(HQ)]
59	    bias = {name: (cx.brow[:, i * E:(i + 1) * E], inv[:]) for i, name in enumerate(order)}
60	    cx.h1[ch] = SimpleNamespace(at=lambda k: h1[:, k, :], rstd=tables[:, 2], tables=tables, bias=bias, finish=finish)
61	def residual(cx, ch):
62	    nc = cx.nc
63	    ps = cx.bank(f"ps_res{ch}", BF16, 0, 0)
64	    for k in range(KT):
65	        nc.tensor.transpose(ps[:, k * OT:(k + 1) * OT], cx.xin[ch][:OT, k * P:(k + 1) * P], cx.ident[:OT, :OT])
66	    nc.scalar.copy(cx.x[ch][:].rearrange("p k t -> p (k t)"), ps[:, :KT * OT])
67	    yield 400, 0
68	def rstd_of(cx, x, name, by_table):
69	    nc = cx.nc
70	    sq = cx.work.tile([P, KT, OT], BF16, name=name + "_sq", tag="osend", bufs=2)
71	    nc.scalar.activation(out=sq[:], in_=x[:], func=ACTF.Square)
72	    yield 0, 800
73	    ps = cx.bank(name + "_ps", F32, 0 if by_table else 1, 0)
74	    if by_table:
75	        for k in range(KT):
76	            nc.tensor.matmul(ps[:, :OT], cx.ones[:], sq[:, k, :], start=k == 0, stop=k == KT - 1)
77	        r = rstd_by_table(cx, name, ps[:, :OT], OT)
78	        yield 400, 700
79	        return r
80	    for k in range(KT):
81	        nc.tensor.matmul(ps[:OT, 0:1], sq[:, k, :], cx.ones[:, 0:1], start=k == 0, stop=k == KT - 1)
82	    yield 400, 300
83	    return (yield from rstd_by_pow(cx, name, ps[:OT, 0:1]))
84	def scaled(cx, out, x, r, gain, ks):
85	    nc = cx.nc
86	    n = ks.stop - ks.start
87	    t = cx.work.tile([P, KT, OT], F32, name="nrm", tag="nrm", bufs=1)
88	    nc.vector.tensor_tensor(out=t[:, ks], in0=x[:, ks], in1=r.unsqueeze(1).to_broadcast([P, n, OT]), op=ALU.mult)
89	    nc.vector.tensor_tensor(out=out, in0=t[:, ks], in1=gain[:, ks].unsqueeze(2).to_broadcast([P, n, OT]), op=ALU.mult)
90	def later_norm(cx, l, ch):
91	    h1 = cx.h1in[ch]
92	    r = yield from rstd_of(cx, cx.x[ch], f"n1_{l}_{ch}", by_table=False)
93	    scaled(cx, h1[:, 0], cx.x[ch], r, g_a(cx, l), slice(0, KT))
94	    cx.exchange.swap((h1[:, 1], h1[:, 0]))
95	    yield 0, WAIT_H1
96	    whole = lambda i: (cx.rows[:], cx.ident[:, i:i + 1].to_broadcast([P, PT]))
97	    cx.h1[ch] = SimpleNamespace(at=lambda k: h1[:, :, k, :], rstd=None, finish=None, tables=cx.rope[:, ch],
98	                                bias={**{f"q{h}": whole(B_Q + l * HQ + h) for h in range(HQ)}, "k": whole(B_K + l), "v": whole(B_V + l)})
99	def rope_into(cx, out, src, tables, heads):
100	    nc = cx.nc
101	    half = E // 2
102	    shape = [half, heads, PT]
103	    cos, sin = tables[:, 0].unsqueeze(1), tables[:, 1].unsqueeze(1)
104	    a, b = (cx.work.tile([P, heads, PT], F32, name=n, tag=f"{n}{heads}", bufs=1) for n in ("ropea", "ropeb"))
105	    nc.vector.tensor_tensor(out=b[:half], in0=src[half:], in1=sin[half:].to_broadcast(shape), op=ALU.mult)
106	    nc.vector.tensor_tensor(out=b[half:], in0=src[:half], in1=sin[:half].to_broadcast(shape), op=ALU.mult)
107	    nc.vector.tensor_tensor(out=a[:], in0=src, in1=cos.to_broadcast([P, heads, PT]), op=ALU.mult)
108	    nc.vector.tensor_tensor(out=out, in0=a[:], in1=b[:], op=ALU.add)
109	def keys_values(cx, l, ch):
110	    nc, w, h1 = cx.nc, cx.w[l], cx.h1[ch]
~~~

The search in lib listed tile_rust.pyi line 667 for manual_schedule and lines 787 to 815 for reuse_waits. Does a listed engine keep emission order with dependencies still tracked?

~~~text
$ cat -n lib/concourse/tile_rust.pyi | sed -n '665,744p'
(library or docs, not printed)
~~~

Exchange.open closes the earlier block and settles its waits, so a leftover of dinov would be settled in qwen's relink. Who opens, closes, settles or creates an Exchange in src, and does dinov close its own before qwen starts?

~~~text
$ grep -rnE 'Exchange\(|exchange\.(open|close|settle|settle_reads|take|arrive)\b|\.close\(\)|def relink|def hand_on|tile_pool|sbuf_pool|psum_pool' src
src/qwen/ffn.py:109:        cx.out_sem = cx.exchange.take()
src/qwen/ffn.py:112:        cx.exchange.arrive(cx.out_sem)
src/qwen/kernel.py:26:def relink(cx, *landings):
src/qwen/kernel.py:27:    cx.exchange.open([ap for outs, n in landings for ap in outs], sum(n for outs, n in landings))
src/qwen/kernel.py:36:        cx.exchange.settle()
src/qwen/kernel.py:77:    cx.exchange = Exchange(tc)
src/qwen/kernel.py:89:        tc.tile_pool(name="keep", bufs=1) as cx.keep,
src/qwen/kernel.py:90:        tc.tile_pool(name="wts", bufs=1) as cx.wts,
src/qwen/kernel.py:91:        tc.tile_pool(name="work", bufs=1) as cx.work,
src/qwen/kernel.py:92:        tc.tile_pool(name="big", bufs=1) as cx.big,
src/qwen/kernel.py:93:        tc.tile_pool(name="ffn", bufs=4, space=bass.MemoryType.PSUM) as cx.ffn,
src/qwen/kernel.py:94:        tc.psum_pool(name="score", bufs=1) as cx.score,
src/qwen/kernel.py:95:        tc.psum_pool(name="att", bufs=2) as cx.att,
src/qwen/kernel.py:114:        cx.exchange.close()
src/main.py:23:def hand_on(tc, name, y, shape, spec):
src/main.py:42:    exchange = Exchange(tc)
src/common/arena.py:69:        self.sbuf = stack.enter_context(tc.sbuf_pool(name="sbuf", bufs=1, reuse_waits="tile"))
src/common/arena.py:70:        self.psum = stack.enter_context(tc.psum_pool(name="psum", bufs=1, reuse_waits="tile"))
src/common/exchange.py:12:        self.close()
src/clip/main.py:40:    k.exchange = Exchange(k.tc)
src/clip/main.py:41:    k.exchange.open(landing, kinds=exchange_kinds(), reads=READ_SEMS)
src/clip/main.py:80:        tc.sbuf_pool(name="keep", bufs=1) as keep,
src/clip/main.py:81:        tc.sbuf_pool(name="temp", bufs=2) as temp,
src/clip/main.py:82:        tc.psum_pool(name="psum", bufs=1) as psum,
src/clip/main.py:108:            k.exchange.close()
src/dinov/kernel.py:18:    k.exchange.open([k.h, k.gotA, k.gotB], NC + 2)
src/dinov/kernel.py:60:    k.exchange.open(shared, G + NFC + 1 + len(OUT_CHUNKS))
src/dinov/kernel.py:102:    k.exchange.close()
~~~

Dinov closes its exchange at src/dinov/kernel.py line 102; the lib lines on manual_schedule gave no ordering rule, and reuse_waits stayed unread. Attn.py line 59 makes brow the layer 0 bias of k, v and every q head. Does the check report outputs off the reference once zero_fills clears brow after its three loads?

## Verdict

1. The change moves qwen into dinov's arena and shares the constants and the Exchange. It also moves the brow memset from identity, before load_params, to zero_fills, after load_params and load_positions.
2. Before: kernel.py 103-104 cleared brow (setup.py 82), then load_params put b_k, b_v and b_q of layer 0 into brow[0:1] (setup.py 68-70). The clear came first.
3. Now the DMAs come first and memset(brow[:]) follows. It covers partition 0, so a memset kept in emission order, likely with a tracked wait, leaves zeros.
4. attn.py 58-60 hands brow to k, v and all q heads of layer 0 as the bias operand, so these biases vanish. Reference lines 55-57 add them. Layer 1 reads rows (attn.py 96-98); the rows memset starts at 64, while the loads end at B_V + LAYERS = 62 + 2 = 64, so rows survives.
5. Placement: dinov's kept, queue and most wide slots end by gates; its small, early, late and right slots end by down, where qwen's rows start at chains. Banks likewise. These give no static overlap.
6. Exchange: dinov closes at kernel.py 102, and open settles leftovers.
7. Open: reuse_waits across tags, the qwen bias scale (cut off in line 19) and the tolerance. Lost biases weigh most: likely nonzero, hence wrong outputs.

Forecast: wrong values.

## The check

~~~text
tile_stack_dinov_qwen_clip.py: 36 modules, 3423 lines
Relative error of output 0 in the simulator: 2.994e-03
Relative error of output 1 in the simulator: 2.257e-01
Relative error of output 2 in the simulator: 2.659e-01
E   AssertionError: relative error 2.256700e-01 > 2e-2 in output 1
E   assert 0.22566995064384426 < 0.02
1 failed
~~~

## Finding the cause

Output 0 holds at 2.994e-03 and output 1 fails at 2.257e-01 against 2e-2, which answers that qwen's output is off the reference. From the diff's hunk, in which exact order do load_params, load_positions and zero_fills stand in the changed kernel, with what before the first relink?

~~~text
$ cat -n src/qwen/kernel.py | sed -n '84,106p'
84	    return cx
85	def run(tc, tiles, exchange, consts, ins, out):
86	    nc = tc.nc
87	    cx = context(tc, tiles, exchange, consts, ins, out)
88	    with tc.manual_schedule(engines={ENG.PE, ENG.Activation, ENG.DVE, ENG.Pool}):
89	        alloc(cx)
90	        load_x(cx, 0)
91	        load_kv(cx, 0)
92	        load_rope(cx)
93	        nc.scalar.preload_act_table_set("natural_log_exp_and_others")
94	        load_params(cx)
95	        load_positions(cx)
96	        zero_fills(cx)
97	        relink(cx, *(landing(cx, 0, ch, pair=False) for ch in range(CHUNKS)))
98	        cx.drv.expect(ARRIVALS)
99	        cx.drv.spawn(after_setup(cx), rank=0, wait=6400)
100	        for ch in range(CHUNKS):
101	            cx.drv.spawn(chain(cx, 0, ch), rank=1 + ch, wait=(3200, 9000)[ch])
102	        cx.drv.spawn(main(cx), rank=9)
103	        cx.drv.run()
104	        cx.exchange.close()
~~~

In the diff zero_fills takes over the memsets of brow and rows from identity and those of mask row 0 and v from consts. Which partitions and tiles does each memset in the changed file cover, and do those of brow and rows touch the bytes that load_params fills?

~~~text
$ cat -n src/qwen/setup.py | sed -n '49,82p'
49	def load_positions(cx):
50	    nc, tc = cx.nc, cx.tc
51	    pos = nc.inline_tensor(position_table(), name="positions")
52	    for core in arms(tc, ENG.Pool):
53	        nc.gpsimd.dma_start(out=cx.pos[:], in_=pos[core.rank])
54	B_Q = 2 * LAYERS * KT
55	B_K = B_Q + LAYERS * HQ
56	B_V = B_K + LAYERS
57	def load_params(cx):
58	    nc = cx.nc
59	    at = 0
60	    for name in ("b_k", "b_v", "b_q"):
61	        row = cx.ins[name][0:1, :]
62	        nc.gpsimd.dma_start(out=cx.brow[0:1, at:at + row.shape[1]], in_=row)
63	        at += row.shape[1]
64	    for name, at in (("b_k", B_K), ("b_v", B_V), ("b_q", B_Q), ("g_m", LAYERS * KT), ("g_a", 0)):
65	        src = cx.ins[name].rearrange("l (k p) -> (l k) p", p=P)
66	        nc.gpsimd.dma_start(out=cx.rows[at:at + src.shape[0], :], in_=src)
67	def g_a(cx, l):
68	    return cx.prm[:, l * KT:(l + 1) * KT]
69	def g_m(cx, l):
70	    return cx.prm[:, (LAYERS + l) * KT:(LAYERS + l + 1) * KT]
71	def zero_fills(cx):
72	    nc = cx.nc
73	    nc.vector.memset(cx.brow[:], 0.0)
74	    nc.vector.memset(cx.rows[64:, :], 0.0)
75	    nc.vector.memset(cx.mask[:, 0, :], 0.0)
76	    nc.vector.memset(cx.v[:], 0.0)
77	def params(cx):
78	    nc = cx.nc
79	    ps = cx.bank("ps_prm", BF16, 0, 1)
80	    nc.tensor.transpose(ps[:, :B_Q], cx.rows[:B_Q, :], cx.ident[:B_Q, :B_Q])
81	    nc.vector.tensor_copy(cx.prm[:], ps[:, :B_Q])
82	def rope_tables(cx):
~~~

Attn.py line 59 hands brow slices over as the bias operand, but the lines read so far do not show the matmul. Which lines of src/qwen/attn.py use that bias pair, and for which projections?

~~~text
$ grep -rnE 'bias\b|brow' src/qwen/attn.py
17:    nc.scalar.activation(out=r[:], in_=total, func=ACTF.Ln, scale=1.0 / D, bias=cx.eps[:total.shape[0], 0:1])
38:    nc.scalar.activation(out=r[:, 1:2], in_=r[:, 0:1], func=ACTF.Ln, scale=1.0 / D, bias=cx.eps[:PT])
60:    bias = {name: (cx.brow[:, i * E:(i + 1) * E], inv[:]) for i, name in enumerate(order)}
61:    cx.h1[ch] = SimpleNamespace(at=lambda k: h1[:, k, :], rstd=tables[:, 2], tables=tables, bias=bias, finish=finish)
99:                                bias={**{f"q{h}": whole(B_Q + l * HQ + h) for h in range(HQ)}, "k": whole(B_K + l), "v": whole(B_V + l)})
124:        nc.tensor.matmul(ps[i], *h1.bias[what], start=False, stop=True)
150:            nc.tensor.matmul(ps[:, i * PT:(i + 1) * PT], *h1.bias[f"q{part * 3 + i}"], start=False, stop=True, skip_group_check=True)
179:                             bias=top[:, 0:1], scale=-1.0, accum_out=top[:, 1:2])
~~~

Lines 94 to 96 show load_params, load_positions, zero_fills; setup.py line 73 clears all of brow, whose partition 0 line 62 fills, while line 74 starts at 64. Attn.py lines 124 and 150 multiply the bias pair. Does output 1 return below 2e-2 with the clear ahead of the loads?

The message names output 1 at 2.257e-01 against 2e-2; output 2 is made from it, and output 0 is sound. In src/qwen/kernel.py load_params stands at line 94 and zero_fills at line 96. load_params fills brow[0:1] with b_k, b_v and b_q of layer 0 (setup.py 60-63), then zero_fills clears all partitions of brow (setup.py 73). Attn.py lines 60-61 hand brow on, and lines 124 and 150 multiply it, so layer 0 gets k, v and q without biases. The reference adds them at lines 55-57. The change set this off by removing the call identity(cx), which cleared brow ahead of load_params, and putting that memset into zero_fills at the place of consts(cx).

~~~diff
--- a/src/qwen/kernel.py
+++ b/src/qwen/kernel.py
@@ -91,9 +91,9 @@
         load_kv(cx, 0)
         load_rope(cx)
         nc.scalar.preload_act_table_set("natural_log_exp_and_others")
+        zero_fills(cx)
         load_params(cx)
         load_positions(cx)
-        zero_fills(cx)
         relink(cx, *(landing(cx, 0, ch, pair=False) for ch in range(CHUNKS)))
         cx.drv.expect(ARRIVALS)
         cx.drv.spawn(after_setup(cx), rank=0, wait=6400)
~~~

The brow memset comes first and the three DMAs then write partition 0 over the zeros, so the layer 0 biases reach attention. Output 1 should fall well below 2e-2, output 2 with it, and output 0 should stay near 2.994e-03. The check likely passes.

~~~text
tile_stack_dinov_qwen_clip.py: 36 modules, 3423 lines
Relative error of output 0 in the simulator: 2.994e-03
Relative error of output 1 in the simulator: 5.937e-03
Relative error of output 2 in the simulator: 6.083e-03
1 passed
~~~

The fix was run again with one part left out at a time (lines of the changed kernel):
- src/qwen/kernel.py:94: needed; without it: E   concourse.bass_interp.WorkerFailure: Worker process crashed during simulation: 1 (exit code 1), 2 (exit code 1), 3 (exit code 1), 4 (exit code 1), 5 (exit code 1), 6 (exit code 1), 7 (exit code 1)
- src/qwen/kernel.py:96: needed; without it: E   AssertionError: relative error 2.256700e-01 > 2e-2 in output 1

## Why

In src/qwen/kernel.py the change called zero_fills after load_params. load_params writes b_k, b_v and b_q of layer 0 into brow[0:1] by gpsimd DMA, and zero_fills then set all of brow to zero. src/qwen/attn.py passes slices of brow as bias operands to the layer 0 matmuls for k, v and q, so those biases were lost. Output 1 failed at 2.257e-01; with zero_fills ahead of load_params the check passed, and with the late call kept besides it failed at that error again. The memsets moved together, so the runs do not isolate brow's; in the source, the rows memset starts where the loads into rows end, and those of mask and v followed load_params before the change.

In these runs, clearing all of brow after the loads into its partition 0 failed, and clearing it before them held.

Read before the verdict: src/common/arena.py:1-80, src/qwen/setup.py:28-107, reference.py:8-70, src/qwen/kernel.py:28-107, src/common/exchange.py:1-80, src/qwen/attn.py:31-110, lib/concourse/tile_rust.pyi:665-744.
